# Will this change to a Trainium2 kernel pass its check?

The kernel runs 4 model parts in a row (aimv2, gmlpb, mamba370, rnnt) on the 8 cores of one Trainium2 chip. It is written with Tile and Bass and kept as a source tree under src/, which a build step joins into one file. The check builds it, runs it in the instruction-level simulator with the race detector on, and compares the outputs with a reference. The source before the change passes.

## The change

~~~diff
--- a/src/aimv2/attention.py
+++ b/src/aimv2/attention.py
@@ -105,7 +105,7 @@
         columns = vectors.turn(k, k.bank[1:3])
         lane, c = turned[2]
         lane.hold(nc.tensor, c)
-        warm(k, k.bank[3], 7)
+        warm(k, k.bank[3], 5)
         finished(k, "goff", *added[2:])
         finished(k, ["wsum", "wdiag", "prow"], (k.pe, counts[3]))
         finished(k, "wposT", *turned[2:])
--- a/src/aimv2/dense.py
+++ b/src/aimv2/dense.py
@@ -8,7 +8,7 @@
 from src.gmlpb.loads import constants
 from src.gmlpb.position import Turn, pad
 from src.mamba370 import weights
-ISSUE = {1: "down01", 2: "win1", 4: "win2", 5: "win0"}
+ISSUE = {1: "down01", 2: "win1", 4: "win2", 5: "down11"}
 def dense(k):
     nc = k.nc
     with section(k, "aimv2_dense"):
@@ -49,35 +49,31 @@
         k.dve.hold(nc.tensor, ready[-2])
         pieces = [(k.bank[0], slice(0, 384)), (k.bank[4], slice(384, 512))]
         counts = [first_sums(k, 0, bank, cols=cols, late=(gate_up.GROUPS[-1][0], ready[-1])) for bank, cols in pieces]
-        sums = gate_up.later(k, 0, (k.bank[1], k.bank[2]))
-        ready = dense_in.norm_in(k, [(lambda i=i, p=p: first_out(k, 0, *p, counts[i]), p[1]) for i, p in enumerate(pieces)], k.bank[4])
-        k.stream.issue("down10")
-        nc.scalar.preload_act_table_set(GELU)
-        left = gate_up.later_out(k, 0, (k.bank[1], k.bank[2]), sums)
         k.io[0].hold(nc.tensor, rows)
         k.io[0].hold(nc.vector, rows)
-        done = dense_in.second_half(k, ready, [k.bank[b] for b in (0, 4, 1)], left)
+        seconds = k.bank[5:8]
+        dense_in.open_second(k, seconds)
+        ready = dense_in.norm_in(k, [(lambda i=i, p=p: first_out(k, 0, *p, counts[i]), p[1]) for i, p in enumerate(pieces)], k.bank[4])
+        nc.scalar.preload_act_table_set(GELU)
+        done = dense_in.second_half(k, ready, seconds)
         nc.scalar.preload_act_table_set(LN_EXP)
         c = dense_in.norm_second(k, done)
         ready = dense_in.rstd_second(k, c)
         send = dense_in.scale_second(k, ready)
         finished(k, "gvn", (k.dve, send))
         nc.scalar.preload_act_table_set(GELU)
-        banks = [k.bank[b] for b in (3, 6, 7)]
-        k.act.hold(nc.tensor, done[0])
+        banks = [k.bank[b] for b in (3, 0, 1)]
         counts = dense_in.first_half(k, banks)
-        k.pe.hold(nc.sync, counts[-1])
-        k.stream.issue("down11")
-        k.act.hold(nc.tensor, done[2])
-        turn.tiles(k.bank[0:2], 2)
-        sums = gate_up.later(k, 1, (k.bank[2], k.bank[4]))
-        dense_in.gelu_first(k, counts, banks)
-        gelued = k.act.n
+        k.act.hold(nc.tensor, done[1])
+        turn.tiles(seconds[0:2], 2)
+        sums = gate_up.later(k, 0, (k.bank[2], k.bank[4]))
+        gelued = list(dense_in.gelu_first(k, counts, banks))
         for _ in range(2):
             turned = turn.copy(nc.vector, k.dve)
-        end = gate_up.later_out(k, 1, (k.bank[2], k.bank[4]), sums)
+        end = gate_up.later_out(k, 0, (k.bank[2], k.bank[4]), sums)
         finished(k, "wposT", turned)
-        finished(k, ["bank0", "bank1"], turned)
-        finished(k, "bank2", (k.dve, end))
-        finished(k, "bank3", (k.act, gelued))
+        for b, c in zip((3, 0, 1), gelued):
+            finished(k, f"bank{b}", (k.act, c))
+        finished(k, ["bank2", "bank4"], (k.dve, end))
+        finished(k, ["bank5", "bank6"], turned)
 
--- a/src/aimv2/gate_up.py
+++ b/src/aimv2/gate_up.py
@@ -1,10 +1,10 @@
 from src.common.dims import ABC, ACT, ALU, D, OWN
 from src.common.lanes import Ring
 AHEAD = [(0, 3), (3, 3)]
-WHOLE = [(6, 2)]
-PART = [(8, 5), (13, 5), (18, 4)]
+WHOLE = [(6, 2), (8, 2), (10, 2)]
+PART = [(12, 5), (17, 5)]
 GROUPS = AHEAD + WHOLE + PART
-LATER = [(8, 4), (12, 5), (17, 5)]
+LATER = PART
 FIRST, LAST, ALL = (0, ABC), (ABC, D), (0, OWN)
 def _weight(k, which, f):
     if f < 20:
@@ -57,8 +57,8 @@
     sg_read = {}
     for g, (f0, cnt) in enumerate(GROUPS):
         pair = banks.take(nc.tensor)
-        tokens, width = (FIRST, OWN) if g < 2 else (ALL, OWN) if g < 3 else (FIRST, ABC)
-        read = _sums(k, pair, (f0, cnt), tokens, width, g < 3)
+        tokens, width = (FIRST, OWN) if g < 2 else (ALL, OWN) if g < 5 else (FIRST, ABC)
+        read = _sums(k, pair, (f0, cnt), tokens, width, g < 5)
         sg = k[f"sg{g % 2}"][:].rearrange("p i t -> p (i t)")[:, 0:width * cnt].rearrange("p (i t) -> p i t", t=width)
         view = [p[:, 0:width * cnt].rearrange("p (i t) -> p i t", t=width) for p in pair]
         k.pe.hold(nc.scalar, read[0])
--- a/src/aimv2/project.py
+++ b/src/aimv2/project.py
@@ -39,8 +39,9 @@
         view, c = flip(k, bank, k["h2_1"][:], 128, 4)
         k.pe.hold(nc.vector, c)
         gain = column(k, "aimv2_g_m", 8)
-        for t in range(8):
-            last = nc.vector.tensor_scalar(k["h2T"][:, t, ABC:ABC + D], view[:, t % 4, D * (t // 4):D * (t // 4) + D], gain[:, t:t + 1], None, ALU.mult)
+        for n in range(2):
+            tiles = slice(4 * n, 4 * n + 4)
+            last = nc.vector.tensor_tensor(k["h2T"][:, tiles, ABC:ABC + D], view[:, :, D * n:D * n + D], gain[:, tiles].unsqueeze(2).to_broadcast([128, 4, D]), ALU.mult)
         return k.dve, k.dve(last)
     def root(self):
         k, nc, dve, st = self.k, self.k.nc, self.k.dve, self.k["stats2"]
@@ -58,9 +59,11 @@
             k.dve.hold(nc.tensor, self.scaled[n])
             view, c = flip(k, banks[n], k["h2_0"][:, 512 * n:512 * n + 512], ABC, 4)
             k.pe.hold(engine, c)
-            for t in range(4):
-                to, g = k["h2T"][:, 4 * n + t, 0:ABC], gain[:, 4 * n + t:4 * n + t + 1]
-                last = engine.activation(to, view[:, t], ACT.Copy, scale=g) if engine is nc.scalar else engine.tensor_scalar(to, view[:, t], g, None, ALU.mult)
+            if engine is nc.vector:
+                last = engine.tensor_tensor(k["h2T"][:, 4:8, 0:ABC], view, gain[:, 4:8].unsqueeze(2).to_broadcast([128, 4, ABC]), ALU.mult)
+            else:
+                for t in range(4):
+                    last = engine.activation(k["h2T"][:, t, 0:ABC], view[:, t], ACT.Copy, scale=gain[:, t:t + 1])
             out.append((lane, lane(last)))
         return out
 
--- a/src/gmlpb/dense_in.py
+++ b/src/gmlpb/dense_in.py
@@ -19,20 +19,20 @@
     dve.hold(nc.tensor, c)
     view, c = flip(k, bank, xn[:], ABC, 4)
     return flip_out(k, k["ghT"][:], view, c, column(k, "gmlpb_g_a0", 8))
-def second_half(k, ready, banks, free):
+def open_second(k, banks):
+    for j in range(3):
+        k.nc.tensor.matmul(banks[j][0:ABC, :], k["ones"][32:33, 0:ABC], k["brow"][32:33, 512 * j:512 * j + 512], start=True, stop=False)
+def second_half(k, ready, banks):
     nc, pe, act = k.nc, k.pe, k.act
     done = []
     for j in range(3):
         ps = banks[j]
         (name, c0, n), = _weight(k, HALF + 512 * j, 512)
         k.stream.ready(nc.tensor, name)
-        if j == 2:
-            k.dve.hold(nc.tensor, free)
         for kt in range(4):
             k.dve.hold(nc.tensor, ready - 3 + kt)
-            nc.tensor.matmul(ps[0:ABC, :], k["ghT"][:, kt, :], k[name][:, kt, c0:c0 + n], start=kt == 0, stop=False)
-        c = pe(nc.tensor.matmul(ps[0:ABC, :], k["ones"][32:33, 0:ABC], k["brow"][32:33, 512 * j:512 * j + 512], start=False, stop=True))
-        pe.hold(nc.scalar, c)
+            last = nc.tensor.matmul(ps[0:ABC, :], k["ghT"][:, kt, :], k[name][:, kt, c0:c0 + n], start=False, stop=kt == 3)
+        pe.hold(nc.scalar, pe(last))
         done.append(act(nc.scalar.activation(k["gv"][:, 512 * j:512 * j + 512], ps[0:ABC, :], ACT.Gelu_apprx_tanh)))
     return done
 def norm_second(k, done):
@@ -65,5 +65,5 @@
         k.pe.hold(k.nc.scalar, counts[g])
         for i in range(cnt):
             last = k.nc.scalar.activation(k["uT"][:, u0 + i, :], banks[g][:, ABC * i:ABC * i + ABC], ACT.Gelu_apprx_tanh, bias=k["ucols"][:, u0 + i:u0 + i + 1])
-        k.act(last)
+        yield k.act(last)
 
--- a/src/gmlpb/dense_out.py
+++ b/src/gmlpb/dense_out.py
@@ -1,9 +1,10 @@
 from src.aimv2 import gate_up
-from src.aimv2.down import first_out, release, rest_out, rest_sums
+from src.aimv2.down import first_out, release
 from src.common.dims import ABC, ALU, LN_EXP
-from src.common.pe import Feed, warm
+from src.common.pe import warm
 from src.common.section import behind, finished, section
 from src.mamba370.own import norm_in, turned
+from src.rnnt import drive, loop
 def dense_out(k):
     nc, pe, dve = k.nc, k.pe, k.dve
     with section(k, "gmlpb_out"):
@@ -26,14 +27,14 @@
             for t in range(4 * g, 4 * g + 4):
                 mm = nc.tensor.matmul(k.bank[5][0:ABC, :], prod[:, t, :], k[f"wout{t // 6}"][:, t % 6, :], start=False, stop=t == 11)
         c = pe(mm)
-        multiplied = gate_up.later_mul(k, 2, k.bank[0:2])
+        multiplied = gate_up.later_mul(k, 1, (k.bank[3], k.bank[0]))
         finished(k, "hid", (dve, multiplied))
         for h in range(2):
             k.stream.release(f"wout{h}", pe, c)
         pe.hold(nc.vector, c)
         added = dve(nc.vector.tensor_tensor(y[:], k.bank[5][0:ABC, :], k["y0_0"][:, 0:512], ALU.add))
         finished(k, "y1", (dve, added))
-        k.first.take(8)
+        k.first.take(9)
         sent = norm_in(k, added, k.bank[6])
         finished(k, "send4", (dve, sent))
         dve.hold(nc.tensor, multiplied)
@@ -41,15 +42,13 @@
         finished(k, "y1T", (k.act, copied))
         k.first.drain()
         summed = pe.n
-        rest = Feed(rest_sums(k, k.bank[0], 0, 8))
-        rest.drain()
         first_out(k, 1, k.bank[7], count=summed)
-        summed = pe.n
+        state = loop.first(k, k.bank[3])
+        drive.bias_columns(k)
         release(k, 0)
         last = warm(k, k.bank[4], 1, 64)
         k.pool(nc.gpsimd.memset(k["pre"][:, :, 0:4], 0.0))
-        rest_out(k, k.bank[0], summed, "x1_1")
-        finished(k, ["bank0", "bank1", "bank5", "bank6", "bank7"], (pe, summed), (dve, dve.n), (k.act, copied))
+        finished(k, ["bank0", "bank1", "bank3", "bank5", "bank6", "bank7"], (pe, summed), (dve, dve.n), (k.act, copied))
         finished(k, "bank4", (pe, last))
         behind(k)
 
--- a/src/gmlpb/spatial.py
+++ b/src/gmlpb/spatial.py
@@ -5,6 +5,7 @@
 from src.common.section import behind, finished, section
 from src.gmlpb.config import parts
 from src.mamba370.weights import tap_diagonals
+BANKS = (3, 0, 1, 2)
 def spatial(k):
     nc, pe = k.nc, k.pe
     with section(k, "gmlpb_spatial"):
@@ -12,7 +13,7 @@
         copied, started = [], False
         for q in range(2):
             for th in range(2):
-                ps = k.bank[2 * q + th]
+                ps = k.bank[BANKS[2 * q + th]]
                 for c in range(8):
                     for rows, cols in parts(q):
                         mm = nc.tensor.matmul(ps[rows, 0:384], recv[:, c, cols], wposT[:, c, 384 * th:384 * th + 384], start=c == 0, stop=c == 7)
@@ -25,15 +26,16 @@
                 copied.append((k.dve, k.dve(nc.vector.scalar_tensor_tensor(k[f"send3_{q}"][:, 4 * th:4 * th + 4, :], out, k["ucols"][:, 12 + q:13 + q], off, ALU.mult, ALU.add))))
         for q in range(2):
             finished(k, f"send3_{q}", copied[2 * q + 1])
-        for b in range(2, 4):
-            finished(k, f"bank{b}", copied[b])
+        for i in range(2, 4):
+            finished(k, f"bank{BANKS[i]}", copied[i])
         behind(k)
         k.dve.hold(nc.vector)
         tap_diagonals(k)
         k.dve.hold(nc.tensor, copied[1][1])
-        sums = gate_up.later(k, 2, k.bank[0:2])
-        gate_up.later_tanh(k, 2, k.bank[0], sums[0])
+        pair = (k.bank[3], k.bank[0])
+        sums = gate_up.later(k, 1, pair)
+        gate_up.later_tanh(k, 1, pair[0], sums[0])
         k.first = Feed(first_pieces(k, 1, k.bank[7]))
-        k.first.take(4)
+        k.first.take(3)
         finished(k, "bank7", (pe, sums[1]))
 
--- a/src/mamba370/partial.py
+++ b/src/mamba370/partial.py
@@ -14,13 +14,12 @@
         for f in range(2):
             last = g.tensor_scalar(k["mwos"][:, f], k["mwos"][:, f], column(k, "own_g_o", 2)[:, f:f + 1], None, ALU.mult)
         self.s.mark("wo", k.pool, last)
-    def product(self, t):
+    def product(self, t, f):
         k, s, nc = self.k, self.s, self.k.nc
         number, reader = BANKS[t]
         s.need(nc.tensor, "wo", reader)
-        for f in range(2):
-            s.need(nc.tensor, f"F{f}")
-            last = nc.tensor.matmul(k.bank[number][:], k["mwos"][:, f, 128 * t:128 * t + 128], k[f"send5_{f}"][:].rearrange("p c l -> p (c l)"), start=f == 0, stop=f == 1)
+        s.need(nc.tensor, f"F{f}")
+        last = nc.tensor.matmul(k.bank[number][:], k["mwos"][:, f, 128 * t:128 * t + 128], k[f"send5_{f}"][:].rearrange("p c l -> p (c l)"), start=f == 0, stop=f == 1)
         s.mark(f"Y{t}", k.pe, last)
     def out(self, t, engine, lane):
         k, s = self.k, self.s
--- a/src/mamba370/sequence.py
+++ b/src/mamba370/sequence.py
@@ -1,6 +1,5 @@
 from src.common.dims import LN_EXP
 from src.common.lanes import Steps
-from src.common.pe import warm
 from src.common.section import behind, finished, section
 from src.mamba370 import link, steps
 from src.mamba370.mix import Mix
@@ -87,12 +86,12 @@
         mix.finish(0)
         nc.scalar.preload_act_table_set(LN_EXP)
         mix.join(3)
-        s.need(nc.tensor, "behind")
-        warm(k, bank[0], 4)
+        for t in range(4):
+            part.product(t, 0)
         mix.product(3)
         mix.finish(1)
         for t in range(4):
-            part.product(t)
+            part.product(t, 1)
             part.out(t, *(act if t % 2 else dve))
         for b, name in ((1, "Uz1"), (4, "F1"), (5, "X2"), (6, "X3")):
             finished(k, f"bank{b}", s.at[name])
--- a/src/rnnt/drive.py
+++ b/src/rnnt/drive.py
@@ -4,8 +4,7 @@
 GATES = (("r", 0, 4), ("n", 2, 5), ("z", 1, 6))
 def sums(k, bank):
     return k.bank[bank][:, 0:4 * A].rearrange("p (t a) -> p t a", t=4)
-def biases(k, ready):
-    k.dve.hold(k.nc.tensor, ready)
+def biases(k):
     for _, gate, bank in GATES:
         mm(k, sums(k, bank), k["ident"][:], k["rbias"][:, 4 * gate:4 * gate + 4].unsqueeze(2).to_broadcast([128, 4, A]), True)
 def bias_columns(k):
--- a/src/rnnt/last.py
+++ b/src/rnnt/last.py
@@ -5,14 +5,12 @@
 from src.mamba370 import own
 from src.rnnt import drive, loop, mlp
 LOADS = {0: "rup0", 2: "rup1", 4: "rdn0", 6: "rdn1"}
+REST = (2, 1, 1, 1, 1, 1, 1, 2, 0, 1)
 def last(k):
     nc = k.nc
     with section(k, "last"):
-        nc.scalar.preload_act_table_set(LN_EXP)
-        drive.bias_columns(k)
-        state = loop.first(k, k.bank[5])
-        drive.biases(k, state)
-        first_n = loop.early(k, state)
+        drive.biases(k)
+        first_n = loop.early(k)
         padded = k.pool(nc.gpsimd.memset(k["trC"][:], 0.0))
         gained = own.gained(k)
         product = Feed(own.w_out(k, gained, k.bank[2]))
@@ -23,7 +21,7 @@
         ready = own.add(k, scale, k.bank[2], k.pe.n, "y2T0")
         driven = drive.drive(k, ready)
         k.pool.hold(nc.vector, padded)
-        at, rest = {}, Feed(rest_sums(k, k.bank[0], 8, 22))
+        at, rest = {}, Feed(rest_sums(k, k.bank[0], 0, 22))
         def between(i):
             if i in LOADS:
                 k.pe.hold(nc.sync)
@@ -32,11 +30,10 @@
                 at["rows"] = own.rows(k, at.get("second", ready), k.bank[2], f"y2T{i // 4}")
             if i in (1, 2):
                 at["sums"] = own.add_up(k, i - 1, k.bank[3])
-            if i:
-                rest.take(1)
-            if i == 7:
+            rest.take(REST[i])
+            if i == 9:
                 at["rest"] = k.pe.n
-                release(k, 1, 2)
+                release(k, 0, 1, 2)
             if i == 8:
                 mlp.early(k, k.dve.n)
             if i == 9:
@@ -46,7 +43,7 @@
                 own.rows_out(k, at["rows"], k.bank[2], i // 4)
             if i == 2:
                 at["second"] = own.add(k, scale, k.bank[3], at["sums"], "y2T1")
-            if i == 7:
+            if i == 9:
                 rest_out(k, k.bank[0], at["rest"], "y0_1")
         end = loop.loop(k, driven, first_n, between, after)
         nc.scalar.preload_act_table_set(LN_EXP)
--- a/src/rnnt/loop.py
+++ b/src/rnnt/loop.py
@@ -21,8 +21,7 @@
     k.pe.hold(nc.vector, c)
     dve(nc.vector.tensor_copy(k["h0T"][:], view))
     return dve(nc.vector.tensor_copy(k["state0"][:], view))
-def early(k, ready):
-    k.dve.hold(k.nc.tensor, ready)
+def early(k):
     k.stream.ready(k.nc.tensor, "rback0", "rback1")
     return {bank: _back(k, bank, gate, k["h0T"], 0) for bank, gate in BACK}[N]
 def loop(k, driven, first_n, between, after):
--- a/src/rnnt/plan.py
+++ b/src/rnnt/plan.py
@@ -3,9 +3,9 @@
 from src.common.dims import BF16, F32, SEQ
 from src.rnnt.config import DIM
 PLAN = {
-    "rbias": (W + 44160, [128, 12], BF16),
-    "h0T": (W + 44192, [128, 4, SEQ], BF16),
-    **{n: (W + 44256 + 96 * i, [128, 4, SEQ], F32) for i, n in enumerate(("state0", "state1", "rg", "zg", "ng", "rn", "rn2", "gap", "part"))},
+    "rbias": (W + 46464, [128, 12], BF16),
+    "h0T": (W + 46496, [128, 4, SEQ], BF16),
+    **{n: (W + 46560 + 96 * i, [128, 4, SEQ], F32) for i, n in enumerate(("state0", "state1", "rg", "zg", "ng", "rn", "rn2", "gap", "part"))},
     "trC": (W + 53536, [128, 4, 64], BF16),
     "bmd": (CONST + 1664, [128, DIM], BF16),
     "x3": (W + 54048, [128, 4, 64], F32),
~~~

## Review

The diff moves groups between GROUPS and LATER in gate_up.py, shifts feed counts and banks, and moves tiles in rnnt/plan.py. This look, from the names in the diff, asks where later, first_pieces, rest_sums, release, GROUPS and LATER are defined and used in src/aimv2.

~~~text
$ grep -rnE 'later|first_pieces|rest_sums|release\(|GROUPS|LATER|WHOLE|rest_out|first_out|first_sums' src/aimv2
src/aimv2/down.py:5:def first_pieces(k, n, bank, lo=0, hi=TILES, cols=slice(0, 512), late=(TILES, 0)):
src/aimv2/down.py:15:def first_sums(k, *args, **kwargs):
src/aimv2/down.py:16:    Feed(first_pieces(k, *args, **kwargs)).drain()
src/aimv2/down.py:18:def first_out(k, n, bank, cols=slice(0, 512), count=None):
src/aimv2/down.py:24:def rest_sums(k, bank, lo, hi):
src/aimv2/down.py:34:def release(k, *pieces):
src/aimv2/down.py:37:            k.stream.release(f"down{n}{j}", k.pe, k.pe.n)
src/aimv2/down.py:38:def rest_out(k, bank, count, name):
src/aimv2/project.py:28:                k.stream.release(f"wo{j}", k.pe, c)
src/aimv2/dense.py:2:from src.aimv2.down import first_out, first_sums
src/aimv2/dense.py:51:        counts = [first_sums(k, 0, bank, cols=cols, late=(gate_up.GROUPS[-1][0], ready[-1])) for bank, cols in pieces]
src/aimv2/dense.py:52:        sums = gate_up.later(k, 0, (k.bank[1], k.bank[2]))
src/aimv2/dense.py:53:        ready = dense_in.norm_in(k, [(lambda i=i, p=p: first_out(k, 0, *p, counts[i]), p[1]) for i, p in enumerate(pieces)], k.bank[4])
src/aimv2/dense.py:56:        left = gate_up.later_out(k, 0, (k.bank[1], k.bank[2]), sums)
src/aimv2/dense.py:73:        sums = gate_up.later(k, 1, (k.bank[2], k.bank[4]))
src/aimv2/dense.py:78:        end = gate_up.later_out(k, 1, (k.bank[2], k.bank[4]), sums)
src/aimv2/gate_up.py:4:WHOLE = [(6, 2)]
src/aimv2/gate_up.py:6:GROUPS = AHEAD + WHOLE + PART
src/aimv2/gate_up.py:7:LATER = [(8, 4), (12, 5), (17, 5)]
src/aimv2/gate_up.py:28:                k.stream.release(f"{m}{f // 4}", k.pe, k.pe.n)
src/aimv2/gate_up.py:30:                k.stream.release("gu5", k.pe, k.pe.n)
src/aimv2/gate_up.py:34:def later(k, g, pair):
src/aimv2/gate_up.py:35:    return _sums(k, pair, LATER[g], LAST, D)
src/aimv2/gate_up.py:37:    return bank[:, 0:D * LATER[g][1]].rearrange("p (i t) -> p i t", t=D)
src/aimv2/gate_up.py:38:def later_tanh(k, g, bank, count):
src/aimv2/gate_up.py:41:    return k.act(k.nc.scalar.activation(k["dth"][:, 0:LATER[g][1]], _tokens(g, bank), ACT.Tanh, scale=0.5))
src/aimv2/gate_up.py:42:def later_mul(k, g, pair, count=0):
src/aimv2/gate_up.py:43:    nc, (f0, cnt) = k.nc, LATER[g]
src/aimv2/gate_up.py:49:def later_out(k, g, pair, counts):
src/aimv2/gate_up.py:50:    k.act.hold(k.nc.vector, later_tanh(k, g, pair[0], counts[0]))
src/aimv2/gate_up.py:51:    return later_mul(k, g, pair, counts[1])
src/aimv2/gate_up.py:58:    for g, (f0, cnt) in enumerate(GROUPS):
src/aimv2/gate_up.py:73:    return [sg_read[g] for g in range(len(GROUPS))]
~~~

The list placed later, later_mul and GROUPS in src/aimv2/gate_up.py. This look, from those lines, asks how wide each group is in its bank, when each weight tile is released, and which counts order the sg tiles and the bank pairs.

~~~text
$ cat -n src/aimv2/gate_up.py | sed -n '1,75p'
1	from src.common.dims import ABC, ACT, ALU, D, OWN
2	from src.common.lanes import Ring
3	AHEAD = [(0, 3), (3, 3)]
4	WHOLE = [(6, 2)]
5	PART = [(8, 5), (13, 5), (18, 4)]
6	GROUPS = AHEAD + WHOLE + PART
7	LATER = [(8, 4), (12, 5), (17, 5)]
8	FIRST, LAST, ALL = (0, ABC), (ABC, D), (0, OWN)
9	def _weight(k, which, f):
10	    if f < 20:
11	        name = f"{('gate', 'up')[which]}{f // 4}"
12	        return name, k[name][:, :, 128 * (f % 4):128 * (f % 4) + 128]
13	    return "gu5", k["gu5"][:, which, :, 128 * (f - 20):128 * (f - 20) + 128]
14	def _sums(k, pair, tiles, tokens, width, free=True):
15	    (f0, cnt), (t0, n) = tiles, tokens
16	    for f in range(f0, f0 + cnt):
17	        counts = []
18	        for which in range(2):
19	            name, w = _weight(k, which, f)
20	            k.stream.ready(k.nc.tensor, name)
21	            at = width * (f - f0) + (t0 if width == OWN else 0)
22	            for kt in range(8):
23	                last = k.nc.tensor.matmul(pair[which][:, at:at + n], w[:, kt, :], k["h2T"][:, kt, t0:t0 + n], start=kt == 0, stop=kt == 7)
24	            if f == f0 + cnt - 1 or f % 4 == 3:
25	                counts.append(k.pe(last))
26	        if free and (f % 4 == 3 or f == 21):
27	            for m in ("gate", "up") if f < 20 else ():
28	                k.stream.release(f"{m}{f // 4}", k.pe, k.pe.n)
29	            if f == 21:
30	                k.stream.release("gu5", k.pe, k.pe.n)
31	    return counts
32	def ahead(k, g, pair):
33	    _sums(k, pair, AHEAD[g], LAST, OWN, False)
34	def later(k, g, pair):
35	    return _sums(k, pair, LATER[g], LAST, D)
36	def _tokens(g, bank):
37	    return bank[:, 0:D * LATER[g][1]].rearrange("p (i t) -> p i t", t=D)
38	def later_tanh(k, g, bank, count):
39	    k.pe.hold(k.nc.scalar, count)
40	    k.dve.hold(k.nc.scalar)
41	    return k.act(k.nc.scalar.activation(k["dth"][:, 0:LATER[g][1]], _tokens(g, bank), ACT.Tanh, scale=0.5))
42	def later_mul(k, g, pair, count=0):
43	    nc, (f0, cnt) = k.nc, LATER[g]
44	    part = k["dpart"][:, 0:cnt]
45	    k.dve(nc.vector.scalar_tensor_tensor(part, k["dth"][:, 0:cnt], 1.0, _tokens(g, pair[0]), ALU.add, ALU.mult))
46	    k.pe.hold(nc.vector, count)
47	    k.dve.hold(nc.vector)
48	    return k.dve(nc.vector.scalar_tensor_tensor(k["hid"][:, f0:f0 + cnt, ABC:OWN], part, 0.5, _tokens(g, pair[1]), ALU.mult, ALU.mult))
49	def later_out(k, g, pair, counts):
50	    k.act.hold(k.nc.vector, later_tanh(k, g, pair[0], counts[0]))
51	    return later_mul(k, g, pair, counts[1])
52	def gate_up(k, ready, behind):
53	    nc, act, dve, hid = k.nc, k.act, k.dve, k["hid"]
54	    banks = Ring([(k.bank[2 * i], k.bank[2 * i + 1]) for i in range(2)])
55	    for lane, c in ready:
56	        lane.hold(nc.tensor, c)
57	    sg_read = {}
58	    for g, (f0, cnt) in enumerate(GROUPS):
59	        pair = banks.take(nc.tensor)
60	        tokens, width = (FIRST, OWN) if g < 2 else (ALL, OWN) if g < 3 else (FIRST, ABC)
61	        read = _sums(k, pair, (f0, cnt), tokens, width, g < 3)
62	        sg = k[f"sg{g % 2}"][:].rearrange("p i t -> p (i t)")[:, 0:width * cnt].rearrange("p (i t) -> p i t", t=width)
63	        view = [p[:, 0:width * cnt].rearrange("p (i t) -> p i t", t=width) for p in pair]
64	        k.pe.hold(nc.scalar, read[0])
65	        if g >= 2:
66	            dve.hold(nc.scalar, sg_read[g - 2])
67	        c = act(nc.scalar.activation(sg, view[0], ACT.Silu))
68	        act.hold(nc.vector, c)
69	        k.pe.hold(nc.vector, read[1])
70	        sg_read[g] = dve(nc.vector.tensor_tensor(hid[:, f0:f0 + cnt, 0:width], sg, view[1], ALU.mult))
71	        banks.give((act, c), (dve, sg_read[g]))
72	        behind(g)
73	    return [sg_read[g] for g in range(len(GROUPS))]
~~~

GROUPS now has seven entries on a Ring of two pairs, so the last group may sit on banks 0 and 1, and the hold on ready[-2] in the dense.py hunk names another group. This look asks which bank is written next and after which hold.

~~~text
$ cat -n src/aimv2/dense.py | sed -n '11,84p'
11	ISSUE = {1: "down01", 2: "win1", 4: "win2", 5: "win0"}
12	def dense(k):
13	    nc = k.nc
14	    with section(k, "aimv2_dense"):
15	        own, turn = Own(k), Turn(k)
16	        k.stream.issue("wout0")
17	        rows = constants(k, k.io[0])
18	        own.last_sums()
19	        own.sums(0)
20	        own.last_root()
21	        c = own.sums(1)
22	        k.pe.hold(nc.sync, c)
23	        k.stream.issue("wpg")
24	        ready = [own.last_turn(k.bank[6])]
25	        own.root()
26	        turn.tiles(k.bank[4:6], 0)
27	        for lane, c in ready:
28	            lane.hold(nc.tensor, c)
29	        gate_up.ahead(k, 0, (k.bank[0], k.bank[1]))
30	        ready += own.turn((k.bank[7], k.bank[6]))
31	        gate_up.ahead(k, 1, (k.bank[2], k.bank[3]))
32	        k.stream.take(nc.vector)
33	        nc.scalar.preload_act_table_set(SILU)
34	        for _ in range(2):
35	            copied = turn.copy(nc.scalar, k.act)
36	        def behind(g):
37	            if g == 0:
38	                pad(k, nc.vector, k.dve, "wposT")
39	            if g in ISSUE:
40	                k.stream.issue(ISSUE[g])
41	            if g == 1:
42	                weights.halves(k)
43	            if 2 <= g <= 4:
44	                weights.fold(k, g - 2)
45	        ready = gate_up.gate_up(k, ready, behind)
46	        nc.scalar.preload_act_table_set(LN_EXP)
47	        k.act(nc.scalar.activation(k["hf"][:], k["spread"][:, vectors.A_LOG], ACT.Exp))
48	        copied[0].hold(nc.tensor, copied[1])
49	        k.dve.hold(nc.tensor, ready[-2])
50	        pieces = [(k.bank[0], slice(0, 384)), (k.bank[4], slice(384, 512))]
51	        counts = [first_sums(k, 0, bank, cols=cols, late=(gate_up.GROUPS[-1][0], ready[-1])) for bank, cols in pieces]
52	        sums = gate_up.later(k, 0, (k.bank[1], k.bank[2]))
53	        ready = dense_in.norm_in(k, [(lambda i=i, p=p: first_out(k, 0, *p, counts[i]), p[1]) for i, p in enumerate(pieces)], k.bank[4])
54	        k.stream.issue("down10")
55	        nc.scalar.preload_act_table_set(GELU)
56	        left = gate_up.later_out(k, 0, (k.bank[1], k.bank[2]), sums)
57	        k.io[0].hold(nc.tensor, rows)
58	        k.io[0].hold(nc.vector, rows)
59	        done = dense_in.second_half(k, ready, [k.bank[b] for b in (0, 4, 1)], left)
60	        nc.scalar.preload_act_table_set(LN_EXP)
61	        c = dense_in.norm_second(k, done)
62	        ready = dense_in.rstd_second(k, c)
63	        send = dense_in.scale_second(k, ready)
64	        finished(k, "gvn", (k.dve, send))
65	        nc.scalar.preload_act_table_set(GELU)
66	        banks = [k.bank[b] for b in (3, 6, 7)]
67	        k.act.hold(nc.tensor, done[0])
68	        counts = dense_in.first_half(k, banks)
69	        k.pe.hold(nc.sync, counts[-1])
70	        k.stream.issue("down11")
71	        k.act.hold(nc.tensor, done[2])
72	        turn.tiles(k.bank[0:2], 2)
73	        sums = gate_up.later(k, 1, (k.bank[2], k.bank[4]))
74	        dense_in.gelu_first(k, counts, banks)
75	        gelued = k.act.n
76	        for _ in range(2):
77	            turned = turn.copy(nc.vector, k.dve)
78	        end = gate_up.later_out(k, 1, (k.bank[2], k.bank[4]), sums)
79	        finished(k, "wposT", turned)
80	        finished(k, ["bank0", "bank1"], turned)
81	        finished(k, "bank2", (k.dve, end))
82	        finished(k, "bank3", (k.act, gelued))
~~~

The look at gate_up.py left the late argument of first_pieces and the accumulation order open, as the dense.py hunk passes GROUPS[-1][0] to it. This look asks which hid tiles are read, in what order, and what each waits for.

~~~text
$ cat -n src/aimv2/down.py | sed -n '1,50p'
1	from src.common.dims import ABC, ALU, D
2	from src.common.pe import Feed
3	from src.common.section import finished
4	TILES = 22
5	def first_pieces(k, n, bank, lo=0, hi=TILES, cols=slice(0, 512), late=(TILES, 0)):
6	    nc = k.nc
7	    for f in range(lo, hi):
8	        if f == late[0]:
9	            k.dve.hold(nc.tensor, late[1])
10	        k.stream.ready(nc.tensor, f"down{n}{f // 8}")
11	        last = nc.tensor.matmul(bank[0:ABC, cols], k["hid"][:, f, 0:ABC], k[f"down{n}{f // 8}"][:, f % 8, cols], start=f == lo, stop=f == hi - 1)
12	        if f == hi - 1:
13	            k.pe(last)
14	        yield
15	def first_sums(k, *args, **kwargs):
16	    Feed(first_pieces(k, *args, **kwargs)).drain()
17	    return k.pe.n
18	def first_out(k, n, bank, cols=slice(0, 512), count=None):
19	    k.pe.hold(k.nc.vector, count)
20	    place = slice(512 * n + cols.start, 512 * n + cols.stop)
21	    c = k.dve(k.nc.vector.tensor_tensor(k["y0_0"][:, place], bank[0:ABC, cols], k["x1_0"][:, place], ALU.add))
22	    finished(k, "y0_0", (k.dve, c))
23	    return c
24	def rest_sums(k, bank, lo, hi):
25	    nc = k.nc
26	    for f in range(lo, hi):
27	        for n in range(2):
28	            k.stream.ready(nc.tensor, f"down{n}{f // 8}")
29	            last = nc.tensor.matmul(bank[D * n:D * n + D, :], k["hid"][:, f, ABC:ABC + D], k[f"down{n}{f // 8}"][:, f % 8, :], start=f == lo, stop=f == hi - 1)
30	        if f == hi - 1:
31	            k.pe(last)
32	        if f % 2:
33	            yield
34	def release(k, *pieces):
35	    for j in pieces:
36	        for n in range(2):
37	            k.stream.release(f"down{n}{j}", k.pe, k.pe.n)
38	def rest_out(k, bank, count, name):
39	    k.pe.hold(k.nc.vector, count)
40	    finished(k, name, (k.dve, k.dve(k.nc.vector.tensor_tensor(k[name][:], bank[:], k["x1_1"][:], ALU.add))))
~~~

The gate_up.py lines use Ring, take and give, with Ring imported from src/common/lanes.py. This look asks how take picks a pair and which counts it holds, and what hold with no count waits for.

~~~text
$ cat -n src/common/lanes.py | sed -n '1,70p'
1	class Lane:
2	    def __init__(self, tc, name):
3	        self.sem, self.n, self.seen = tc.alloc_semaphore(name), 0, {}
4	    def restart(self):
5	        self.n, self.seen = 0, {}
6	    def __call__(self, inst, by=1):
7	        inst.then_inc(self.sem, by)
8	        self.n += by
9	        return self.n
10	    def dma(self, inst):
11	        return self(inst, 16)
12	    def hold(self, engine, count=None):
13	        count = self.n if count is None else count
14	        if count > self.seen.get(engine.engine, 0):
15	            engine.wait_ge(self.sem, count)
16	            self.seen[engine.engine] = count
17	class Ring:
18	    def __init__(self, items):
19	        self.items, self.turn = list(items), -1
20	        self.credit = [None] * len(self.items)
21	    def take(self, *engines):
22	        self.turn += 1
23	        credit = self.credit[self.turn % len(self.items)]
24	        for lane, count in credit or ():
25	            for engine in engines:
26	                lane.hold(engine, count)
27	        return self.items[self.turn % len(self.items)]
28	    def give(self, *credit):
29	        self.credit[self.turn % len(self.items)] = credit
30	class Steps:
31	    def __init__(self, k):
32	        self.k, self.at, self.reader = k, {}, {}
33	    def need(self, engine, *names):
34	        for name in names:
35	            lane, count = self.at[name]
36	            lane.hold(engine, count)
37	    def mark(self, name, lane, inst):
38	        self.at[name] = (lane, lane(inst))
39	    def take(self, engine, buffer, reader):
40	        if buffer in self.reader:
41	            self.need(engine, self.reader[buffer])
42	        self.reader[buffer] = reader
~~~

With seven GROUPS the last pair is banks 0 and 1, while the lane hold on sg_read[5] reaches group 5 on banks 2 and 3 and not group 6; bank 0 is a likely race. Open: Stream issue order after the ISSUE edit, memory of the moved plan.py tiles, and bank ends. This look asks where loads are issued, placed and released.

~~~text
$ grep -rnE 'stream\.(issue|take|release)|def (issue|ready|release|section|behind|finished)|class .*Stream|"down|win0|W \+ 4[4-7]|Stream\(' src
src/main.py:25:    k.stream = Stream(k, schedule.LOADS, schedule.SLOT)
src/aimv2/down.py:10:        k.stream.ready(nc.tensor, f"down{n}{f // 8}")
src/aimv2/down.py:11:        last = nc.tensor.matmul(bank[0:ABC, cols], k["hid"][:, f, 0:ABC], k[f"down{n}{f // 8}"][:, f % 8, cols], start=f == lo, stop=f == hi - 1)
src/aimv2/down.py:28:            k.stream.ready(nc.tensor, f"down{n}{f // 8}")
src/aimv2/down.py:29:            last = nc.tensor.matmul(bank[D * n:D * n + D, :], k["hid"][:, f, ABC:ABC + D], k[f"down{n}{f // 8}"][:, f % 8, :], start=f == lo, stop=f == hi - 1)
src/aimv2/down.py:34:def release(k, *pieces):
src/aimv2/down.py:37:            k.stream.release(f"down{n}{j}", k.pe, k.pe.n)
src/aimv2/project.py:28:                k.stream.release(f"wo{j}", k.pe, c)
src/aimv2/plan.py:18:    **{f"xt{i}": (W + 45056 + 2048 * i, [128, DIM], BF16) for i in range(TILES)},
src/aimv2/plan.py:20:    "diag": (W + 47104, [128, 4, 128], BF16),
src/aimv2/dense.py:11:ISSUE = {1: "down01", 2: "win1", 4: "win2", 5: "win0"}
src/aimv2/dense.py:16:        k.stream.issue("wout0")
src/aimv2/dense.py:23:        k.stream.issue("wpg")
src/aimv2/dense.py:32:        k.stream.take(nc.vector)
src/aimv2/dense.py:36:        def behind(g):
src/aimv2/dense.py:40:                k.stream.issue(ISSUE[g])
src/aimv2/dense.py:54:        k.stream.issue("down10")
src/aimv2/dense.py:70:        k.stream.issue("down11")
src/aimv2/attention.py:43:        k.stream.issue("gate4")
src/aimv2/attention.py:96:        k.stream.issue("gu5")
src/aimv2/loads.py:14:DOWN = [[(f"down{n}{j}", [128, 8, 512], _down(n, j, cnt)) for j, cnt in enumerate((8, 8, 6))] for n in range(2)]
src/aimv2/gate_up.py:28:                k.stream.release(f"{m}{f // 4}", k.pe, k.pe.n)
src/aimv2/gate_up.py:30:                k.stream.release("gu5", k.pe, k.pe.n)
src/common/section.py:3:def section(k, name):
src/common/section.py:18:def finished(k, names, *at):
src/common/section.py:25:def behind(k):
src/common/stream.py:4:class Stream:
src/common/stream.py:25:    def issue(self, upto):
src/common/stream.py:34:    def ready(self, engine, *names):
src/common/stream.py:38:    def release(self, name, lane, count, last=True):
src/gmlpb/dense_in.py:61:        k.stream.release(f"win{j}", pe, pe.n)
src/gmlpb/plan.py:13:    "brow": (W + 47872, [128, HALF], BF16),
src/gmlpb/dense_out.py:25:                k.stream.issue("down12")
src/gmlpb/dense_out.py:32:            k.stream.release(f"wout{h}", pe, c)
src/gmlpb/offset.py:18:        k.stream.release(f"wp{h}", k.pool, c)
src/gmlpb/position.py:14:            k.stream.release(name, k.pool, c)
src/gmlpb/spatial.py:22:                        k.stream.issue("wout1")
src/mamba370/link.py:15:def behind(k, s):
src/mamba370/sequence.py:19:        k.stream.issue("rin1")
src/mamba370/sequence.py:71:        k.stream.release("wf", k.pe, k.pe.n)
(52 lines in all)
~~~

The list named src/common/stream.py:4 for Stream but did not show the order of LOADS or the place of the plan.py tiles. This look asks how issue walks the loads, what it asserts, and where it waits for a slot.

~~~text
$ cat -n src/common/stream.py | sed -n '1,60p'
1	from src.common.arena import RING, SLOT, SLOTS
2	from src.common.lanes import Lane
3	from src.common.section import finished
4	class Stream:
5	    def __init__(self, k, loads, slots):
6	        self.k, self.loads, self.next = k, loads, 0
7	        self.lane = [Lane(k.tc, f"slot{s}") for s in range(SLOTS + 1)]
8	        self.slot = {load[0]: s for load, s in zip(loads, slots, strict=True)}
9	        self.holder, self.freed = {}, set()
10	        self.credit, self.arrival = {}, {}
11	        k.lanes += self.lane
12	        k.loose |= set(self.lane)
13	    def restart(self):
14	        self.credit, self.arrival = {}, {}
15	    def take(self, engine):
16	        name, shape, _ = self.loads[self.next]
17	        s = self.slot[name]
18	        old = self.holder.get(s)
19	        assert old is None or old in self.freed, f"{name} would overwrite {old}, which is still in use"
20	        for lane, count in self.credit.pop(s, ()):
21	            lane.hold(engine, count)
22	        self.holder[s] = name
23	        self.next += 1
24	        return self.k.place(name, RING + SLOT * s, shape)
25	    def issue(self, upto):
26	        k = self.k
27	        while upto not in self.holder.values() or self.holder[self.slot[upto]] != upto:
28	            name, _, parts = self.loads[self.next]
29	            t, lane = self.take(k.nc.sync), self.lane[self.slot[name]]
30	            for where, src in parts(k):
31	                lane.dma(k.nc.sync.dma_start(out=t[where], in_=src))
32	            self.arrival[name] = lane.n
33	            finished(k, name, (lane, lane.n))
34	    def ready(self, engine, *names):
35	        for name in names:
36	            if name in self.arrival:
37	                self.lane[self.slot[name]].hold(engine, self.arrival[name])
38	    def release(self, name, lane, count, last=True):
39	        s = self.slot[name]
40	        arrived = [(self.lane[s], self.arrival[name])] if name in self.arrival else []
41	        finished(self.k, name, *arrived, (lane, count))
42	        if last:
43	            self.credit[s] = ((lane, count),)
44	            self.freed.add(name)
~~~

The list named Stream(k, schedule.LOADS, schedule.SLOT) at src/main.py:25 without the order in it. This look asks in which order the weights are listed and which slot each one has.

~~~text
$ grep -rnE . src/schedule.py
1:from src.aimv2 import loads as aimv2_loads
2:from src.aimv2.attention import attention
3:from src.aimv2.dense import dense
4:from src.common import exchange, outputs
5:from src.common.dims import ABC
6:from src.gmlpb import loads as gmlpb_loads
7:from src.gmlpb.dense_out import dense_out
8:from src.gmlpb.spatial import spatial
9:from src.mamba370 import loads as mamba_loads
10:from src.mamba370.sequence import sequence
11:from src.rnnt.last import last
12:from src.rnnt import loads as rnnt_loads
13:LOADS = [*gmlpb_loads.POSITION, *aimv2_loads.FIRST, mamba_loads.W_IN[0], gmlpb_loads.W_OUT[0], *mamba_loads.W_IN[1:], *aimv2_loads.DOWN[0],
14:         *gmlpb_loads.W_IN, *aimv2_loads.DOWN[1][:2], gmlpb_loads.W_OUT[1], aimv2_loads.DOWN[1][2], mamba_loads.W_OUT[2], *mamba_loads.W_OUT[:2], *rnnt_loads.GATES[2:],
15:         *rnnt_loads.GATES[:2], *rnnt_loads.DENSE]
16:SLOT = [*range(14), 1,
17:        0, 14, 2, 3,
18:        4, 5, 6,
19:        7, 0, 2,
20:        8, 9,
21:        10, 11,
22:        0, 13, 12,
23:        2, 7, 1, 14,
24:        10, 3, 4, 8, 0]
25:def run(k):
26:    attention(k)
27:    turn = "R e S t -> S e R t"
28:    exchange.send(k, (k["recv1a"][:], k["send1a"][:], turn), (k["recv1b"][:], k["send1b"][:], turn))
29:    dense(k)
30:    exchange.send(k, (k["recv2"][0:ABC], k["gvn"][:].rearrange("p (s f) -> p s f", s=8), "R t S f -> S t R f"))
31:    spatial(k)
32:    exchange.send(k, *[(k[f"recv3_{q}"][:], k[f"send3_{q}"][:], "R f S t -> S f R t") for q in range(2)])
33:    dense_out(k)
34:    exchange.send(k, (k["recv4"][:], k["send4"][:], "R p q l -> S p R q l"))
35:    arrived = k.nc.gpsimd.tensor_copy(k["ghalf"][0:1, 0:1], k["recv4"][0:1, 0, 0, 0:1])
36:    early = outputs.gather_early(k, arrived)
37:    sequence(k)
38:    exchange.send(k, *[(k[f"recv5_{f}"][:], k[f"send5_{f}"][:], "R p S l -> S p R l") for f in range(2)])
39:    arrived = k.nc.gpsimd.tensor_copy(k["ghalf"][0:1, 1:2], k["recv5_1"][0:1, 0, 0:1])
40:    with k.tc.issue_after(arrived.ins):
(44 lines in all)
~~~

The list named section, finished and behind in src/common/section.py without their bodies, and the diff renames the banks passed to finished. This look asks whether tiles in a section get automatic waits and what a finished name releases.

~~~text
$ cat -n src/common/section.py | sed -n '1,40p'
1	from contextlib import contextmanager
2	@contextmanager
3	def section(k, name):
4	    for lane in k.lanes:
5	        lane.restart()
6	    k.stream.restart()
7	    k.used, k.early, done = {}, {}, {}
8	    with k.tc.tile_critical(name=name, done=done):
9	        yield
10	        ends = [(lane, lane.n) for lane in k.lanes if lane.n and lane not in k.loose]
11	        for tensor_name, tensor in k.used.items():
12	            for lane, count in k.early.get(tensor_name, ends):
13	                done.setdefault((lane.sem, count), []).append(tensor[:])
14	        for lane in k.lanes:
15	            if lane.n:
16	                done.setdefault((lane.sem, lane.n), [])
17	    k.used = None
18	def finished(k, names, *at):
19	    last = {}
20	    for lane, count in at:
21	        last[lane] = max(count, last.get(lane, 0))
22	    at = tuple(last.items())
23	    for n in [names] if isinstance(names, str) else names:
24	        k.early[n] = at
25	def behind(k):
26	    t = k["scrap"]
27	    k.dve(k.nc.vector.memset(t[0:1, 0:1], 0.0))
28	    k.act(k.nc.scalar.copy(t[32:33, 0:1], k["eps"][32:33, :]))
29	    if k.pool.n:
30	        k.pool.hold(k.nc.gpsimd)
31	        k.pool(k.nc.gpsimd.memset(t[64:65, 0:1], 0.0))
~~~

Section.py showed a tile_critical block without added waits; schedule.py gave down10 and down11 slots 8 and 9. Automatic waits inside are thus likely absent. Open is the memory of rbias, h0T and state0, moved to W + 46464 onward. This look asks what mamba370 places near it.

~~~text
$ grep -rnE 'W \+' src/mamba370
src/mamba370/plan.py:6:    "dtap": (W + 41856, [128, 16, 128], BF16),
src/mamba370/plan.py:7:    "dskip": (W + 45952, [128, 2, 128], BF16),
src/mamba370/plan.py:8:    "hn": (W + 16896, [AB, 512], BF16),
src/mamba370/plan.py:9:    "mjunk": (W + 17920, [AB, 512], BF16),
src/mamba370/plan.py:10:    "send4": (W + 18944, [128, 4, AB], BF16),
src/mamba370/plan.py:11:    "mstats": (W + 64896, [128, 8], F32),
src/mamba370/plan.py:13:    "mhT": (W + 20448, [128, 4, T], BF16),
src/mamba370/plan.py:14:    "pre": (W + 24544, [128, 4, 516], BF16),
src/mamba370/plan.py:15:    "u": (W + 28672, [128, 4, T], BF16),
src/mamba370/plan.py:16:    "zs": (W + 9728, [128, 2, T], BF16),
src/mamba370/plan.py:20:    "run3": (W + 47872, [12, T], BF16),
src/mamba370/plan.py:21:    "runc": (W + 51968, [128, 4, 4], F32),
src/mamba370/plan.py:22:    "dtc": (W + 52032, [128, 4, 4], F32),
src/mamba370/plan.py:23:    "vd": (W + 52096, [128, 4, 4, 64], BF16),
src/mamba370/plan.py:24:    "gt": (W + 54144, [128, 1280], BF16),
src/mamba370/plan.py:25:    "fd0": (W + 56704, [128, 1280], BF16),
src/mamba370/plan.py:26:    "fd1": (W + 16896, [128, 1280], BF16),
src/mamba370/plan.py:27:    "lt0": (W + 59264, [128, 1280], BF16),
src/mamba370/plan.py:28:    "lt1": (W + 61824, [128, 1280], BF16),
src/mamba370/plan.py:29:    "dg0": (W + 6144, [128, 4, 128], F32),
src/mamba370/plan.py:30:    "dg1": (W + 49920, [128, 4, 128], F32),
src/mamba370/plan.py:32:    "th1": (W + 1024, [128, T], BF16),
src/mamba370/plan.py:33:    "th2": (W + 2048, [128, T], BF16),
src/mamba370/plan.py:34:    "th3": (W + 3072, [128, T], BF16),
src/mamba370/plan.py:40:    "sendb_1": (W + 2048, [128, CORES, 2, AB], BF16),
src/mamba370/plan.py:43:    "gfull": (W + 20480, [128, 2, CORES, AB], BF16),
src/mamba370/plan.py:44:    "mg": (W + 24576, [128, 2, CORES, AB], BF16),
src/mamba370/plan.py:45:    "sq": (W + 26624, [128, 2, CORES, AB], BF16),
src/mamba370/plan.py:46:    "y2": (W + 22528, [AB, DIM], BF16),
src/mamba370/plan.py:47:    "y1T": (W + 19712, [128, 4, AB], BF16),
src/mamba370/plan.py:48:    "mrs": (W + 6144, [128, AB], F32),
src/mamba370/plan.py:49:    "mpart": (W + 6400, [128, 4, AB], F32),
src/mamba370/plan.py:50:    "y2T0": (W + 7424, [128, 4, AB], BF16),
src/mamba370/plan.py:51:    "y2T1": (W + 8192, [128, 4, AB], BF16),
~~~

Schedule.py named aimv2_loads.FIRST but not its order, and take in stream.py asserts that the old holder is freed. This look asks which weights hold slots 8 and 9 when down10 and down11 are issued after group 5.

~~~text
$ cat -n src/aimv2/loads.py | sed -n '1,40p'
1	import concourse.bass as bass
2	from src.common.dims import A, AB, ABC, B, C, D
3	ALL = slice(None)
4	def _cols(name, lo, n, k0=0, k1=1024):
5	    return lambda k: [(ALL, k.ins[name][k0:k1, lo:lo + n].rearrange("(k p) n -> p k n", p=128))]
6	def _two(lo, n):
7	    return lambda k: [((ALL, i), k.ins[f"aimv2_w_{m}"][:, lo:lo + n].rearrange("(k p) n -> p k n", p=128)) for i, m in enumerate(("gate", "up"))]
8	def _down(n, j, cnt):
9	    return lambda k: [((ALL, slice(0, cnt)), k.ins["aimv2_w_down"][1024 * j:1024 * j + 128 * cnt, 512 * n:512 * n + 512].rearrange("(k p) n -> p k n", p=128))]
10	FIRST = [(f"wo{j}", [128, 4, 1024], _cols("aimv2_w_o", 0, 1024, 512 * j, 512 * j + 512)) for j in range(2)]
11	for _j in range(5):
12	    FIRST += [(f"{m}{_j}", [128, 8, 512], _cols(f"aimv2_w_{m}", 512 * _j, 512)) for m in ("gate", "up")]
13	FIRST += [("gu5", [128, 2, 8, 256], _two(2560, 256))]
14	DOWN = [[(f"down{n}{j}", [128, 8, 512], _down(n, j, cnt)) for j, cnt in enumerate((8, 8, 6))] for n in range(2)]
15	def x_tile(k, i):
16	    k.io[i].dma(k.nc.sync.dma_start(out=k[f"xt{i}"][:], in_=k.ins["aimv2_x"][128 * i:128 * i + 128, :]))
17	def gain(k, lane):
18	    lane.dma(k.nc.sync.dma_start(out=k["garows"][:], in_=k.ins["aimv2_g_a"].rearrange("(p k) -> p k", k=8)))
19	def qkv_weight(k, n, lane):
20	    lane.dma(k.nc.sync.dma_start(out=k["wqkv"][:, "qkv".index(n)], in_=k.ins[f"aimv2_w_{n}"].rearrange("(p k) n -> p k n", k=8)))
21	def own_rows(k, lane, pid):
22	    nc, x, abc, d = k.nc, k.ins["aimv2_x"], k["xo_0"], k["xo_1"]
23	    lane.dma(nc.gpsimd.dma_start(out=abc[0:A, :], in_=x[0:480, :].rearrange("(i r) f -> i r f", i=10)[:, bass.ds(pid * 6, 6), :]))
24	    for out, lo, hi, n in ((abc[A:AB, :], 480, 512, B), (abc[AB:ABC, :], 512, 768, C)):
25	        lane.dma(nc.gpsimd.dma_start(out=out, in_=x[lo:hi, :][bass.ds(pid * n, n), :]))
26	    for n in range(2):
27	        lane.dma(nc.gpsimd.dma_start(out=d[D * n:D * n + D, :], in_=x[768:1280, 512 * n:512 * n + 512][bass.ds(pid * D, D), :]))
28	    return lane.n
~~~

Behind in dense.py calls weights.fold and weights.halves between the groups, and nothing read yet shows whether they put a wait on the tensor queue. This look asks which engines fold uses and what it holds.

~~~text
$ cat -n src/mamba370/weights.py | sed -n '1,60p'
1	from src.common.dims import ALU
2	from src.common.vectors import SKIP, column
3	def halves(k):
4	    taps = column(k, "taps", 16)
5	    k.dve.hold(k.nc.vector)
6	    k.dve(k.nc.vector.tensor_scalar(taps, taps, 0.5, None, ALU.mult))
7	    k.dve(k.nc.vector.tensor_scalar(k["ghalf"][:], column(k, "mamba370_g_a", 8)[:, 4:8], 0.5, None, ALU.mult))
8	def fold(k, part):
9	    nc, dve, wf, cols = k.nc, k.dve, k["wf"], column(k, "mamba370_g_a", 8)
10	    name, src, n = ("wpg", k["wpg"], 260) if part == 2 else ("wzv", k["wzv"][:, part], 256)
11	    k.stream.ready(nc.vector, name)
12	    lo, g, half = 256 * part, k["ghalf"][:] if part == 0 else cols[:, 4:8], (0.5, ALU.mult) if part == 0 else (None,)
13	    for kt in range(4):
14	        last = nc.vector.tensor_scalar(wf[:, kt, lo:lo + n], src[:, kt, 0:n], cols[:, kt:kt + 1], half[0], ALU.mult, *half[1:])
15	    dve(last)
16	    dve.hold(nc.vector)
17	    for kt in range(4):
18	        last = nc.vector.scalar_tensor_tensor(wf[:, kt, lo:lo + n], src[:, kt + 4, 0:n], g[:, kt:kt + 1], wf[:, kt, lo:lo + n], ALU.mult, ALU.add)
19	    k.stream.release(name, dve, dve(last), last=part > 0)
20	def tap_diagonals(k):
21	    nc = k.nc
22	    for j in range(16):
23	        last = nc.vector.tensor_scalar(k["dtap"][:, j, :], k["ident"][:], column(k, "taps", 16)[:, j:j + 1], None, ALU.mult)
24	    for f in range(2):
25	        last = nc.vector.tensor_scalar(k["dskip"][:, f, :], k["ident"][:], k["spread"][:, SKIP][:, f:f + 1], None, ALU.mult)
26	    k.dve(last)
~~~

Mamba370/plan.py shows dskip ending at W + 46464 (45952 + 128 x 2 x 2 bytes) and run3 at W + 47872; gate_up.py releases gate2 and up2 at f = 11. Fold puts no tensor wait. The question for the check: does the last group's Silu on bank 0 collide with the first down product?

## Verdict

1. The change makes GROUPS seven entries instead of six (gate_up.py:4-6); Ring still alternates two bank pairs (gate_up.py:54, lanes.py:22-27).
2. Before, group 4 used banks 0 and 1 and group 5 banks 2 and 3. dense.py:49 held the tensor engine for ready[-2], group 4's vector product, so bank 0 was free for first_sums.
3. Now group 5 has banks 2 and 3 and group 6 banks 0 and 1. ready[-2] is sg_read[5], which says nothing of group 6's reads of bank 0. ready[-1] is held only at f == GROUPS[-1][0], now 17 (down.py:8-9). The products f = 0 to 16 write bank 0, rows 0:ABC, columns 0:384, with start at f = 0, while group 6's Silu on the scalar engine reads bank 0 (gate_up.py:67).
4. The copied hold at dense.py:48 dates from before gate_up; weights.fold adds no tensor wait; stream.ready waits for loads; section.py:8 opens a tile_critical, which likely adds no waits between its instructions. Nothing read orders step 3.
5. down10 and down11 after group 5: slots 8 and 9 are likely gate2 and up2, released at f = 11 in group 4 (gate_up.py:26-28). Likely closed.
6. rbias, h0T and state0 lie in W + 46464 to 46656, between dskip's end and run3 at 47872; closed for the mamba370 plan, other plans not fully read.
7. Still open: the section ends of the renamed banks, the W_IN releases, the rnnt order without its holds, and the partial products on banks in sequence. Step 3 weighs most: data race.

Forecast: data race.

## The check

~~~text
tile_stack_aimv2_gmlpb_mamba370_rnnt.py: 52 modules, 2240 lines
E   concourse.bass_interp.WorkerRaceCondition: Worker process crashed during simulation: 1 (exit code 1), 2 (exit code 1), 3 (exit code 1), 4 (exit code 1), 5 (exit code 1), 6 (exit code 1), 7 (exit code 1), 8 (exit code 1)
E   Worker 1 raised bass_rust.PsumBankConflict: PSUM bank conflict (core 0): PE WRITE(bank0) and the earlier Activation READ(bank0) both use PSUM bank 0, partitions 0-31, and nothing orders them: the earlier instruction is Activation instruction #103 and engine PE is only synchronized with Activation instructions through #102. Two engines may not access one 2048-byte PSUM bank within the same 32-partition quadrant at the same time, reads included and whether or not their bytes overlap (here partitions 0-127 on Activation and 0-95 on PE): the bank is one single-ported RAM per partition and the hardware does not arbitrate. On trn2 the NEFF runs to completion and NRT reports TRAINIUM_NC_ERROR_TYPE_PSUM_COLLISION (NRT_EXEC_COMPLETED_WITH_ERR, code 1004), a colliding read can return corrupted data and a colliding Activation or DVE write is mostly dropped; measured for every pairing of a PE write, an Activation read or write and a DVE read or write in one block, clean across quadrants and across banks. Order the two with a semaphore wait, or put them on different banks. (neuron-cc's schedu
E   Prior Instruction I-2007 : ACT Activation wait:S[dve]>=97 out=[dt.bfloat16@timed_kernel/sg0_1600_set:[[480, 128], [1, 480]]] in=[dt.float32@bank0_set:[[512, 128], [1, 480]], 0, 1, 0] func=ActivationFunctionType.Silu  update:S[act]++1 layer=timed_kernel
E   Current Instruction I-2016 :  PE Matmult wait:S[slot4]>=32 out=[dt.float32@bank0_set:[[512, 96], [1, 384]]] in=[dt.bfloat16@timed_kernel/down00_1662_set:[[4096, 128], [1, 384]], dt.bfloat16@timed_kernel/hid_1549_set:[[3520, 128], [1, 96]]] start_tensor_calc=True stop_tensor_calc=False tile_size=(128, 128) tile_position=(0, 0)  layer=timed_kernel
E   Prior READ AP: PhysicalAccessPattern(ap=[[512, 128], [1, 480]], offset=0, dtype=dt.float32, dynamic_ap_info=None, memref='bank0', memsetref='bank0_set', shape_register=None, bass_ap=None)
E   Current WRITE AP: PhysicalAccessPattern(ap=[[512, 96], [1, 384]], offset=0, dtype=dt.float32, dynamic_ap_info=None, memref='bank0', memsetref='bank0_set', shape_register=None, bass_ap=None)
E   Prior Instruction Traceback:
E     File "test_sim_stack_aimv2_gmlpb_mamba370_rnnt.py", line 1161, in test_tile_stack_aimv2_gmlpb_mamba370_rnnt
E       _rtest()
E     File "test_sim_stack_aimv2_gmlpb_mamba370_rnnt.py", line 867, in test_tile_stack_aimv2_gmlpb_mamba370_rnnt
E       _ret = tile_stack_aimv2_gmlpb_mamba370_rnnt_kernel(tc, ins, outs)
E     File "src/main.py:26, in tile_stack_aimv2_gmlpb_mamba370_rnnt_kernel
E       schedule__run(k)
E     File "src/schedule.py:29, in schedule__run
E       aimv2_dense__dense(k)
E     File "src/aimv2/dense.py:45, in aimv2_dense__dense
E       ready = aimv2_gate_up__gate_up(k, ready, behind)
E     File "src/aimv2/gate_up.py:67, in aimv2_gate_up__gate_up
E       c = act(nc.scalar.activation(sg, view[0], common_dims__ACT.Silu))
E   Current Instruction Traceback:
E     File "test_sim_stack_aimv2_gmlpb_mamba370_rnnt.py", line 1161, in test_tile_stack_aimv2_gmlpb_mamba370_rnnt
E       _rtest()
E     File "test_sim_stack_aimv2_gmlpb_mamba370_rnnt.py", line 867, in test_tile_stack_aimv2_gmlpb_mamba370_rnnt
E       _ret = tile_stack_aimv2_gmlpb_mamba370_rnnt_kernel(tc, ins, outs)
E     File "src/main.py:26, in tile_stack_aimv2_gmlpb_mamba370_rnnt_kernel
E       schedule__run(k)
E     File "src/schedule.py:29, in schedule__run
E       aimv2_dense__dense(k)
E     File "src/aimv2/dense.py:51, in aimv2_dense__dense
E       counts = [aimv2_down__first_sums(k, 0, bank, cols=cols, late=(aimv2_gate_up__GROUPS[-1][0], ready[-1])) for bank, cols in pieces]
E     File "src/aimv2/down.py:16, in aimv2_down__first_sums
E       common_pe__Feed(aimv2_down__first_pieces(k, *args, **kwargs)).drain()
E     File "src/common/pe.py:35, in drain
E       while self.take():
E     File "src/common/pe.py:27, in take
E       next(self.queue[0])
E     File "src/aimv2/down.py:11, in aimv2_down__first_pieces
E       last = nc.tensor.matmul(bank[0:common_dims__ABC, cols], k["hid"][:, f, 0:common_dims__ABC], k[f"down{n}{f // 8}"][:, f % 8, cols], start=f == lo, stop=f == hi - 1)
E   (The other workers' errors are in this exception's `raised`, and on stderr.)
1 failed
~~~

## Finding the cause

The run shows a PSUM conflict on bank 0: the matmul of down.py:11 against the Silu of gate_up.py:67. If the wide piece moved to bank 2, its reader must end before later writes there. This look asks how norm_in orders the pieces and the tensor engine.

~~~text
$ cat -n src/gmlpb/dense_in.py | sed -n '1,69p'
1	from src.common.dims import ABC, ACT, ALU
2	from src.common.pe import flip, flip_out
3	from src.common.norms import moments, rstd
4	from src.common.vectors import column
5	from src.gmlpb.config import DIM, HALF, U_GROUPS, features
6	def _weight(k, f, n):
7	    out = []
8	    while n:
9	        step = min(n, 1024 - f % 1024)
10	        out.append((f"win{f // 1024}", f % 1024, step))
11	        f, n = f + step, n - step
12	    return out
13	def norm_in(k, pieces, bank):
14	    nc, dve, act = k.nc, k.dve, k.act
15	    x, st, xn = k["y0_0"], k["gstats"], k["gxn"]
16	    c = moments(k, st[:, 0:2], st[:, 8:20], ((dve, add(), x[:, cols]) for add, cols in pieces))
17	    act.hold(nc.vector, rstd(k, st[:, 2:3], st[:, 1:2], [(dve, c)]))
18	    c = dve(nc.vector.tensor_scalar(xn[:], x[:, 0:DIM], st[:, 0:1], st[:, 2:3], ALU.subtract, ALU.mult))
19	    dve.hold(nc.tensor, c)
20	    view, c = flip(k, bank, xn[:], ABC, 4)
21	    return flip_out(k, k["ghT"][:], view, c, column(k, "gmlpb_g_a0", 8))
22	def open_second(k, banks):
23	    for j in range(3):
24	        k.nc.tensor.matmul(banks[j][0:ABC, :], k["ones"][32:33, 0:ABC], k["brow"][32:33, 512 * j:512 * j + 512], start=True, stop=False)
25	def second_half(k, ready, banks):
26	    nc, pe, act = k.nc, k.pe, k.act
27	    done = []
28	    for j in range(3):
29	        ps = banks[j]
30	        (name, c0, n), = _weight(k, HALF + 512 * j, 512)
31	        k.stream.ready(nc.tensor, name)
32	        for kt in range(4):
33	            k.dve.hold(nc.tensor, ready - 3 + kt)
34	            last = nc.tensor.matmul(ps[0:ABC, :], k["ghT"][:, kt, :], k[name][:, kt, c0:c0 + n], start=False, stop=kt == 3)
35	        pe.hold(nc.scalar, pe(last))
36	        done.append(act(nc.scalar.activation(k["gv"][:, 512 * j:512 * j + 512], ps[0:ABC, :], ACT.Gelu_apprx_tanh)))
37	    return done
38	def norm_second(k, done):
39	    st = k["gstats"]
40	    return moments(k, st[:, 0:2], st[:, 8:26], ((k.act, done[j], k["gv"][:, 512 * j:512 * j + 512]) for j in range(3)))
41	def rstd_second(k, ready):
42	    st = k["gstats"]
43	    return rstd(k, st[:, 2:3], st[:, 1:2], [(k.dve, ready)])
44	def scale_second(k, ready):
45	    st = k["gstats"]
46	    k.act.hold(k.nc.vector, ready)
47	    return k.dve(k.nc.vector.tensor_scalar(k["gvn"][:], k["gv"][:], st[:, 0:1], st[:, 2:3], ALU.subtract, ALU.mult))
48	def first_half(k, banks):
49	    nc, pe, out = k.nc, k.pe, []
50	    for g, (u0, cnt) in enumerate(U_GROUPS):
51	        for i in range(cnt):
52	            pieces = [w for f, n in features(u0 + i) for w in _weight(k, f, n)]
53	            k.stream.ready(nc.tensor, *[name for name, *_ in pieces])
54	            for kt in range(4):
55	                lo = 0
56	                for name, c0, n in pieces:
57	                    last = nc.tensor.matmul(banks[g][lo:lo + n, ABC * i:ABC * i + ABC], k[name][:, kt, c0:c0 + n], k["ghT"][:, kt, :], start=kt == 0, stop=kt == 3)
58	                    lo += n
59	        out.append(pe(last))
60	    for j in range(3):
61	        k.stream.release(f"win{j}", pe, pe.n)
62	    return out
63	def gelu_first(k, counts, banks):
64	    for g, (u0, cnt) in enumerate(U_GROUPS):
65	        k.pe.hold(k.nc.scalar, counts[g])
66	        for i in range(cnt):
67	            last = k.nc.scalar.activation(k["uT"][:, u0 + i, :], banks[g][:, ABC * i:ABC * i + ABC], ACT.Gelu_apprx_tanh, bias=k["ucols"][:, u0 + i:u0 + i + 1])
68	        yield k.act(last)
~~~

Beside norm_in, the changed dense.py decides who writes banks 2, 0 and 1 after the first sums. This look asks for the present lines 45 to 80, to see each later writer of those banks and the holds before it.

~~~text
$ cat -n src/aimv2/dense.py | sed -n '45,80p'
45	        ready = gate_up.gate_up(k, ready, behind)
46	        nc.scalar.preload_act_table_set(LN_EXP)
47	        k.act(nc.scalar.activation(k["hf"][:], k["spread"][:, vectors.A_LOG], ACT.Exp))
48	        copied[0].hold(nc.tensor, copied[1])
49	        k.dve.hold(nc.tensor, ready[-2])
50	        pieces = [(k.bank[0], slice(0, 384)), (k.bank[4], slice(384, 512))]
51	        counts = [first_sums(k, 0, bank, cols=cols, late=(gate_up.GROUPS[-1][0], ready[-1])) for bank, cols in pieces]
52	        k.io[0].hold(nc.tensor, rows)
53	        k.io[0].hold(nc.vector, rows)
54	        seconds = k.bank[5:8]
55	        dense_in.open_second(k, seconds)
56	        ready = dense_in.norm_in(k, [(lambda i=i, p=p: first_out(k, 0, *p, counts[i]), p[1]) for i, p in enumerate(pieces)], k.bank[4])
57	        nc.scalar.preload_act_table_set(GELU)
58	        done = dense_in.second_half(k, ready, seconds)
59	        nc.scalar.preload_act_table_set(LN_EXP)
60	        c = dense_in.norm_second(k, done)
61	        ready = dense_in.rstd_second(k, c)
62	        send = dense_in.scale_second(k, ready)
63	        finished(k, "gvn", (k.dve, send))
64	        nc.scalar.preload_act_table_set(GELU)
65	        banks = [k.bank[b] for b in (3, 0, 1)]
66	        counts = dense_in.first_half(k, banks)
67	        k.act.hold(nc.tensor, done[1])
68	        turn.tiles(seconds[0:2], 2)
69	        sums = gate_up.later(k, 0, (k.bank[2], k.bank[4]))
70	        gelued = list(dense_in.gelu_first(k, counts, banks))
71	        for _ in range(2):
72	            turned = turn.copy(nc.vector, k.dve)
73	        end = gate_up.later_out(k, 0, (k.bank[2], k.bank[4]), sums)
74	        finished(k, "wposT", turned)
75	        for b, c in zip((3, 0, 1), gelued):
76	            finished(k, f"bank{b}", (k.act, c))
77	        finished(k, ["bank2", "bank4"], (k.dve, end))
78	        finished(k, ["bank5", "bank6"], turned)
~~~

Dense_in.py shows first_out's addition before the normalisation whose ghT result second_half waits for (lines 16 to 33), so bank 2 is read out before gate_up.later writes it at dense.py:69. The question: does the kernel pass with the wide piece in bank 2?

The message names a tensor-engine write to bank 0 (down.py:11, from dense.py:51) not ordered after the scalar engine's Silu read (gate_up.py:67). In the new gate_up.py WHOLE has three groups instead of one and PART two instead of three, which makes seven groups over a Ring of two pairs. Group 5 takes banks 2 and 3, and group 6 takes banks 0 and 1. dense.py:49 holds the tensor engine for ready[-2], now group 5's vector product, which follows its Silu and frees bank 2. The vector product of group 6 is awaited only at f = 17 (down.py:8-9). dense.py:50 still places the 384-column piece in bank 0, so its product f = 0 starts while group 6's Silu may be reading. Bank 2 is the matching free bank for that piece, and keeps the overlap with group 6.

~~~diff
--- a/src/aimv2/dense.py
+++ b/src/aimv2/dense.py
@@ -47,7 +47,7 @@
         k.act(nc.scalar.activation(k["hf"][:], k["spread"][:, vectors.A_LOG], ACT.Exp))
         copied[0].hold(nc.tensor, copied[1])
         k.dve.hold(nc.tensor, ready[-2])
-        pieces = [(k.bank[0], slice(0, 384)), (k.bank[4], slice(384, 512))]
+        pieces = [(k.bank[2], slice(0, 384)), (k.bank[4], slice(384, 512))]
         counts = [first_sums(k, 0, bank, cols=cols, late=(gate_up.GROUPS[-1][0], ready[-1])) for bank, cols in pieces]
         k.io[0].hold(nc.tensor, rows)
         k.io[0].hold(nc.vector, rows)
~~~

The conflict on bank 0 should vanish, since the hold at dense.py:49 covers bank 2 and the f = 17 hold frees banks 0 and 1 before first_half. The whole check likely passes; the least-read parts are the section ends and the rnnt and sequence changes.

~~~text
tile_stack_aimv2_gmlpb_mamba370_rnnt.py: 52 modules, 2240 lines
E   concourse.bass_interp.WorkerRaceCondition: Worker process crashed during simulation: 1 (exit code 1), 2 (exit code 1), 3 (exit code 1), 4 (exit code 1), 5 (exit code 1), 6 (exit code 1), 7 (exit code 1), 8 (exit code 1)
E   Worker 1 raised bass_rust.RaceCondition: Single-core race (core 0)
E   WRITE(timed_kernel/rup1_4299) without proper synchronization with prior op READ(timed_kernel/down00_1662) which is PE instruction #1819, but this WRITE is only synchronized with PE instructions through #1810. The current op is SDMA packets on HWDGE queue of SP (qSPDynamicHW) engines 0,1,2,3,4,5,6,7,8,9,10,11,12,13,14,15 (#85 on engine 0).
E   Prior Instruction I-4312 :  PE Matmult out=[dt.float32@bank0_set:[[512, 64], [1, 512]]] in=[dt.bfloat16@timed_kernel/down00_1662_set+3072:[[4096, 128], [1, 512]], dt.bfloat16@timed_kernel/hid_1549_set+1056:[[3520, 128], [1, 64]]] start_tensor_calc=False stop_tensor_calc=False tile_size=(128, 64) tile_position=(0, 0)  layer=timed_kernel
E   Current Instruction I-4300 :  SP DMACopy wait:S[slot4]>=32 out=[dt.bfloat16@timed_kernel/rup1_4299_set:[[4096, 128], [1024, 4], [1, 256]]] in=[dt.bfloat16@rnnt_w_mup_set+1024:[[2048, 128], [262144, 4], [1, 256]]] queue=qSPDynamicHW mode=Copy oob_is_err=True cce_op=AluOpType.bypass single_packet=False ant_dge_precooked=True  update:S[slot4]+=16 layer=timed_kernel
E   Prior READ AP: PhysicalAccessPattern(ap=[[4096, 128], [1, 512]], offset=3072, dtype=dt.bfloat16, dynamic_ap_info=None, memref='timed_kernel/down00_1662', memsetref='timed_kernel/down00_1662_set', shape_register=None, bass_ap=None)
E   Current WRITE AP: PhysicalAccessPattern(ap=[[4096, 128], [1024, 4], [1, 256]], offset=0, dtype=dt.bfloat16, dynamic_ap_info=None, memref='timed_kernel/rup1_4299', memsetref='timed_kernel/rup1_4299_set', shape_register=None, bass_ap=None)
E   Shadow view of prior READ:2472
E   Shadow view of current WRITE:2474
E   Prior Instruction Traceback:
E     File "test_sim_stack_aimv2_gmlpb_mamba370_rnnt.py", line 1161, in test_tile_stack_aimv2_gmlpb_mamba370_rnnt
E       _rtest()
E     File "test_sim_stack_aimv2_gmlpb_mamba370_rnnt.py", line 867, in test_tile_stack_aimv2_gmlpb_mamba370_rnnt
E       _ret = tile_stack_aimv2_gmlpb_mamba370_rnnt_kernel(tc, ins, outs)
E     File "src/main.py:26, in tile_stack_aimv2_gmlpb_mamba370_rnnt_kernel
E       schedule__run(k)
E     File "src/schedule.py:43, in schedule__run
E       rnnt_last__last(k)
E     File "src/rnnt/last.py:48, in rnnt_last__last
E       end = rnnt_loop__loop(k, driven, first_n, between, after)
E     File "src/rnnt/loop.py:56, in rnnt_loop__loop
E       between(i)
E     File "src/rnnt/last.py:33, in between
E       rest.take(rnnt_last__REST[i])
E     File "src/common/pe.py:27, in take
E       next(self.queue[0])
E     File "src/aimv2/down.py:29, in aimv2_down__rest_sums
E       last = nc.tensor.matmul(bank[common_dims__D * n:common_dims__D * n + common_dims__D, :], k["hid"][:, f, common_dims__ABC:common_dims__ABC + common_dims__D], k[f"down{n}{f // 8}"][:, f % 8, :], start=f == lo, stop=f == hi - 1)
E   Current Instruction Traceback:
E     File "test_sim_stack_aimv2_gmlpb_mamba370_rnnt.py", line 1161, in test_tile_stack_aimv2_gmlpb_mamba370_rnnt
E       _rtest()
E     File "test_sim_stack_aimv2_gmlpb_mamba370_rnnt.py", line 867, in test_tile_stack_aimv2_gmlpb_mamba370_rnnt
E       _ret = tile_stack_aimv2_gmlpb_mamba370_rnnt_kernel(tc, ins, outs)
E     File "src/main.py:26, in tile_stack_aimv2_gmlpb_mamba370_rnnt_kernel
E       schedule__run(k)
E     File "src/schedule.py:43, in schedule__run
E       rnnt_last__last(k)
E     File "src/rnnt/last.py:48, in rnnt_last__last
E       end = rnnt_loop__loop(k, driven, first_n, between, after)
E     File "src/rnnt/loop.py:56, in rnnt_loop__loop
...
E     File "src/common/stream.py:31, in issue
E       lane.dma(k.nc.sync.dma_start(out=t[where], in_=src))
E   caused by RuntimeError: in instruction I-4300: OpDebugInfo(OpDebugInfoData { op_name: None, tensorizer_id: None, filename: Some("tile_stack_aimv2_gmlpb_mamba370_rnnt.py"), lineno: Some(274), bass_funcname: Some("common_stream__Stream.issue"), kernel_name: Some("test_tile_stack_aimv2_gmlpb_mamba370_rnnt:timed_kernel"), 
E   (The other workers' errors are in this exception's `raised`, and on stderr.)
1 failed
~~~

The bank 0 conflict is gone. Now the rup1 load overwrites down00 in slot 4 while rest_sums still reads it in last. dense_out releases piece 0 though its rest_sums was removed there. This look asks how often REST takes f steps before each load.

~~~text
$ cat -n src/rnnt/last.py | sed -n '1,70p'
1	from src.aimv2.down import release, rest_out, rest_sums
2	from src.common.dims import LN_EXP, SIGMOID
3	from src.common.pe import Feed, warm
4	from src.common.section import behind, finished, section
5	from src.mamba370 import own
6	from src.rnnt import drive, loop, mlp
7	LOADS = {0: "rup0", 2: "rup1", 4: "rdn0", 6: "rdn1"}
8	REST = (2, 1, 1, 1, 1, 1, 1, 2, 0, 1)
9	def last(k):
10	    nc = k.nc
11	    with section(k, "last"):
12	        drive.biases(k)
13	        first_n = loop.early(k)
14	        padded = k.pool(nc.gpsimd.memset(k["trC"][:], 0.0))
15	        gained = own.gained(k)
16	        product = Feed(own.w_out(k, gained, k.bank[2]))
17	        product.take()
18	        scale = own.scale(k, gained, k.bank[3])
19	        product.drain()
20	        nc.scalar.preload_act_table_set(SIGMOID)
21	        ready = own.add(k, scale, k.bank[2], k.pe.n, "y2T0")
22	        driven = drive.drive(k, ready)
23	        k.pool.hold(nc.vector, padded)
24	        at, rest = {}, Feed(rest_sums(k, k.bank[0], 0, 22))
25	        def between(i):
26	            if i in LOADS:
27	                k.pe.hold(nc.sync)
28	                k.stream.issue(LOADS[i])
29	            if i in (0, 4):
30	                at["rows"] = own.rows(k, at.get("second", ready), k.bank[2], f"y2T{i // 4}")
31	            if i in (1, 2):
32	                at["sums"] = own.add_up(k, i - 1, k.bank[3])
33	            rest.take(REST[i])
34	            if i == 9:
35	                at["rest"] = k.pe.n
36	                release(k, 0, 1, 2)
37	            if i == 8:
38	                mlp.early(k, k.dve.n)
39	            if i == 9:
40	                warm(k, k.bank[2], 2)
41	        def after(i):
42	            if i in (0, 4):
43	                own.rows_out(k, at["rows"], k.bank[2], i // 4)
44	            if i == 2:
45	                at["second"] = own.add(k, scale, k.bank[3], at["sums"], "y2T1")
46	            if i == 9:
47	                rest_out(k, k.bank[0], at["rest"], "y0_1")
48	        end = loop.loop(k, driven, first_n, between, after)
49	        nc.scalar.preload_act_table_set(LN_EXP)
50	        end = mlp.mlp(k, end)
51	        finished(k, "y3", (k.dve, end))
52	        behind(k)
~~~

Schedule.py gives the rnnt DENSE loads slots 10, 3, 4, 8 and 0, and DENSE comes from src/rnnt. This look asks which name gets which slot, and where each is first read, to see which loads reuse the down slots 4, 5, 6, 8, 9 and 11.

~~~text
$ grep -rnE 'rup|rdn|rback|rin|DENSE|GATES|W_OUT|wo[0-9]' src/rnnt
src/rnnt/drive.py:4:GATES = (("r", 0, 4), ("n", 2, 5), ("z", 1, 6))
src/rnnt/drive.py:8:    for _, gate, bank in GATES:
src/rnnt/drive.py:14:    k.stream.ready(nc.tensor, "rin0", "rin1")
src/rnnt/drive.py:17:    for name, gate, bank in GATES:
src/rnnt/drive.py:21:                last = mm(k, out[:, t], k[f"rin{kt // 2}"][:, kt % 2, gate, 128 * t:128 * t + 128], xT[:, kt, 0:A], False, kt == 3)
src/rnnt/drive.py:24:        k.stream.release(f"rin{h}", pe, pe.n)
src/rnnt/last.py:7:LOADS = {0: "rup0", 2: "rup1", 4: "rdn0", 6: "rdn1"}
src/rnnt/loop.py:16:            last = mm(k, out[:, t], k[f"rback{kt // 2}"][:, kt % 2, gate, 128 * t:128 * t + 128], state[:, kt, :], bank == N and t == kt == 0, kt == 3)
src/rnnt/loop.py:25:    k.stream.ready(k.nc.tensor, "rback0", "rback1")
src/rnnt/loop.py:59:        k.stream.release(f"rback{h}", pe, pe.n)
src/rnnt/mlp.py:61:    k.stream.ready(nc.tensor, "rup0", "rup1", "rdn0", "rdn1")
src/rnnt/mlp.py:69:                last = nc.tensor.matmul(bank[:, 64 * i:64 * i + 64], k[f"rup{f // 8}"][:, kt, 128 * (f % 8):128 * (f % 8) + 128], k["rhT"][:, kt], start=kt == 0, stop=kt == 3)
src/rnnt/mlp.py:92:            last = _rows(k, j, slice(0, 256), k["rhid"][:, f, :], k[f"rdn{f // 8}"][:, f % 8, 256 * j:256 * j + 256], False, f == 15)
src/rnnt/mlp.py:94:    for name in ("rwo", "rup0", "rup1", "rdn0", "rdn1"):
src/rnnt/loads.py:6:GATES = [(f"rin{h}", [128, 2, 3, 512], _gates("rnnt_w_in", h)) for h in range(2)]
src/rnnt/loads.py:7:GATES += [(f"rback{h}", [128, 2, 3, 512], _gates("rnnt_w_back", h)) for h in range(2)]
src/rnnt/loads.py:8:DENSE = [("rwo", [128, 4, 512], _plain("rnnt_w_o", 0, 512, 0, 512))]
src/rnnt/loads.py:9:DENSE += [(f"rup{h}", [128, 4, 1024], _plain("rnnt_w_mup", 1024 * h, 1024, 0, 512)) for h in range(2)]
src/rnnt/loads.py:10:DENSE += [(f"rdn{h}", [128, 8, 512], _plain("rnnt_w_mdown", 0, 512, 1024 * h, 1024 * h + 1024)) for h in range(2)]
~~~

The traceback runs through the call of between at rnnt/loop.py:56, and the load waits on tensor counts at last.py:27. This look asks where between is called in each step and what each step needs, so a later load can be placed.

~~~text
$ cat -n src/rnnt/loop.py | sed -n '1,80p'
1	from src.common.dims import ACT, ALU, SEQ, STEPS
2	from src.common.pe import flip, mm
3	from src.rnnt import drive
4	R, N, Z, DRIVE_N = 4, 1, 6, 5
5	BACK = ((R, 0), (N, 2), (Z, 1))
6	def _sums(k, bank, i):
7	    if bank == N:
8	        return k.bank[N][:, 0:4 * SEQ].rearrange("p (t b) -> p t b", t=4)
9	    return _slot(drive.sums(k, bank), i)
10	def _slot(t, i):
11	    return t[:, :, SEQ * i:SEQ * i + SEQ]
12	def _back(k, bank, gate, state, i):
13	    out = _sums(k, bank, i)
14	    for t in range(4):
15	        for kt in range(4):
16	            last = mm(k, out[:, t], k[f"rback{kt // 2}"][:, kt % 2, gate, 128 * t:128 * t + 128], state[:, kt, :], bank == N and t == kt == 0, kt == 3)
17	    return k.pe(last)
18	def first(k, bank):
19	    nc, dve = k.nc, k.dve
20	    view, c = flip(k, bank, k["h0"][:], SEQ, 4)
21	    k.pe.hold(nc.vector, c)
22	    dve(nc.vector.tensor_copy(k["h0T"][:], view))
23	    return dve(nc.vector.tensor_copy(k["state0"][:], view))
24	def early(k):
25	    k.stream.ready(k.nc.tensor, "rback0", "rback1")
26	    return {bank: _back(k, bank, gate, k["h0T"], 0) for bank, gate in BACK}[N]
27	def loop(k, driven, first_n, between, after):
28	    nc, pe, act, dve = k.nc, k.pe, k.act, k.dve
29	    rg, zg, ng, rn, rn2, gap, part = (k[n] for n in ("rg", "zg", "ng", "rn", "rn2", "gap", "part"))
30	    done, moved = {R: driven["r"], N: max(first_n, driven["n"]), Z: driven["z"]}, 0
31	    for i in range(STEPS):
32	        old, new = k[f"state{i % 2}"], k[f"state{1 - i % 2}"]
33	        if i:
34	            dve.hold(nc.tensor, moved)
35	            done = {bank: _back(k, bank, gate, _slot(k["trC"], i - 1), i) for bank, gate in BACK}
36	        pe.hold(nc.scalar, done[R])
37	        c = act(nc.scalar.activation(rg[:], _sums(k, R, i), ACT.Sigmoid))
38	        act.hold(nc.vector, c)
39	        pe.hold(nc.vector, done[N])
40	        dve(nc.vector.tensor_tensor(rn[:], rg[:], _sums(k, N, i), ALU.mult))
41	        dve.hold(nc.vector)
42	        c = dve(nc.vector.tensor_tensor(rn2[:], rn[:], _sums(k, DRIVE_N, i), ALU.add))
43	        dve.hold(nc.scalar, c)
44	        c = act(nc.scalar.activation(ng[:], rn2[:], ACT.Tanh))
45	        pe.hold(nc.scalar, done[Z])
46	        read = act(nc.scalar.activation(zg[:], _sums(k, Z, i), ACT.Sigmoid))
47	        act.hold(nc.vector, c)
48	        dve(nc.vector.tensor_tensor(gap[:], old[:], ng[:], ALU.subtract))
49	        act.hold(nc.vector, read)
50	        dve.hold(nc.vector)
51	        dve(nc.vector.tensor_tensor(part[:], zg[:], gap[:], ALU.mult))
52	        dve.hold(nc.vector)
53	        moved = dve(nc.vector.tensor_tensor(_slot(k["trC"], i), ng[:], part[:], ALU.add))
54	        if i + 1 < STEPS:
55	            dve(nc.vector.tensor_tensor(new[:], ng[:], part[:], ALU.add))
56	        between(i)
57	        after(i)
58	    for h in range(2):
59	        k.stream.release(f"rback{h}", pe, pe.n)
60	    return moved
~~~

The early release of piece 0 stands in dense_out in the diff, beside the removed rest_sums. This look asks for the present lines around it and whether anything else there depends on the release.

~~~text
$ cat -n src/gmlpb/dense_out.py | sed -n '10,55p'
10	    with section(k, "gmlpb_out"):
11	        nc.scalar.preload_act_table_set(LN_EXP)
12	        prod, y = k["prod"], k["y1"]
13	        u, row = k["uT"], slice(96, 97)
14	        k.stream.ready(nc.tensor, "wout0", "wout1")
15	        nc.tensor.matmul(k.bank[5][0:ABC, :], k["ones"][row, 0:ABC], k["brow"][row, 0:512], start=True, stop=False)
16	        for g in range(3):
17	            tiles = slice(4 * g, 4 * g + 4)
18	            if g < 2:
19	                dve.hold(nc.tensor, dve(nc.vector.tensor_tensor(prod[:, tiles], k["recv3_0"][:, tiles], u[:, tiles], ALU.mult)))
20	            else:
21	                for i in range(2):
22	                    half = slice(64 * i, 64 * i + 64)
23	                    dve.hold(nc.tensor, dve(nc.vector.tensor_tensor(prod[half, tiles], k["recv3_1"][half].rearrange("p (j i) t -> p i j t", i=2)[:, i], u[half, tiles], ALU.mult)))
24	            if g == 0:
25	                dve.hold(nc.sync)
26	                k.stream.issue("down12")
27	            for t in range(4 * g, 4 * g + 4):
28	                mm = nc.tensor.matmul(k.bank[5][0:ABC, :], prod[:, t, :], k[f"wout{t // 6}"][:, t % 6, :], start=False, stop=t == 11)
29	        c = pe(mm)
30	        multiplied = gate_up.later_mul(k, 1, (k.bank[3], k.bank[0]))
31	        finished(k, "hid", (dve, multiplied))
32	        for h in range(2):
33	            k.stream.release(f"wout{h}", pe, c)
34	        pe.hold(nc.vector, c)
35	        added = dve(nc.vector.tensor_tensor(y[:], k.bank[5][0:ABC, :], k["y0_0"][:, 0:512], ALU.add))
36	        finished(k, "y1", (dve, added))
37	        k.first.take(9)
38	        sent = norm_in(k, added, k.bank[6])
39	        finished(k, "send4", (dve, sent))
40	        dve.hold(nc.tensor, multiplied)
41	        copied = turned(k, added, k.bank[1])
42	        finished(k, "y1T", (k.act, copied))
43	        k.first.drain()
44	        summed = pe.n
45	        first_out(k, 1, k.bank[7], count=summed)
46	        state = loop.first(k, k.bank[3])
47	        drive.bias_columns(k)
48	        release(k, 0)
49	        last = warm(k, k.bank[4], 1, 64)
50	        k.pool(nc.gpsimd.memset(k["pre"][:, :, 0:4], 0.0))
51	        finished(k, ["bank0", "bank1", "bank3", "bank5", "bank6", "bank7"], (pe, summed), (dve, dve.n), (k.act, copied))
52	        finished(k, "bank4", (pe, last))
53	        behind(k)
~~~

LOADS issues rup1 at i = 2, before take, when REST has given 2 + 1 pieces, f = 0 to 5. Down00 ends at f = 7, the fourth piece, later in i = 2. The question: does a release and load at i = 3 pass?

The message names the rup1 load (slot 4, issued through last.py:28) overwriting down00, which the tensor engine still reads at down.py:29. The change moved rest_sums f = 0 to 7 from dense_out.py to last.py:24, but dense_out.py:48 still frees piece 0. LOADS issues rup1 at i = 2. One piece covers two f, so down00 and down10 are read out at the fourth; REST gives 2 + 1 + 1 by the end of between(2), after the load. At i = 3 the _back products of loop.py:35 stand behind those reads and carry counts, so the hold at last.py:27 covers them. Slot 8, down10 under rdn0, is loaded at i = 4, also afterwards. The patch moves the release to i = 3 too and puts it before the load, because take asserts that the holder is freed.

~~~diff
--- a/src/gmlpb/dense_out.py
+++ b/src/gmlpb/dense_out.py
@@ -1,5 +1,5 @@
 from src.aimv2 import gate_up
-from src.aimv2.down import first_out, release
+from src.aimv2.down import first_out
 from src.common.dims import ABC, ALU, LN_EXP
 from src.common.pe import warm
 from src.common.section import behind, finished, section
@@ -45,7 +45,6 @@
         first_out(k, 1, k.bank[7], count=summed)
         state = loop.first(k, k.bank[3])
         drive.bias_columns(k)
-        release(k, 0)
         last = warm(k, k.bank[4], 1, 64)
         k.pool(nc.gpsimd.memset(k["pre"][:, :, 0:4], 0.0))
         finished(k, ["bank0", "bank1", "bank3", "bank5", "bank6", "bank7"], (pe, summed), (dve, dve.n), (k.act, copied))
--- a/src/rnnt/last.py
+++ b/src/rnnt/last.py
@@ -4,7 +4,7 @@
 from src.common.section import behind, finished, section
 from src.mamba370 import own
 from src.rnnt import drive, loop, mlp
-LOADS = {0: "rup0", 2: "rup1", 4: "rdn0", 6: "rdn1"}
+LOADS = {0: "rup0", 3: "rup1", 4: "rdn0", 6: "rdn1"}
 REST = (2, 1, 1, 1, 1, 1, 1, 2, 0, 1)
 def last(k):
     nc = k.nc
@@ -23,6 +23,8 @@
         k.pool.hold(nc.vector, padded)
         at, rest = {}, Feed(rest_sums(k, k.bank[0], 0, 22))
         def between(i):
+            if i == 3:
+                release(k, 0)
             if i in LOADS:
                 k.pe.hold(nc.sync)
                 k.stream.issue(LOADS[i])
@@ -33,7 +35,7 @@
             rest.take(REST[i])
             if i == 9:
                 at["rest"] = k.pe.n
-                release(k, 0, 1, 2)
+                release(k, 1, 2)
             if i == 8:
                 mlp.early(k, k.dve.n)
             if i == 9:
~~~

The race between the rup1 load and the down00 read should vanish, and the later rdn0 load over down10 should be ordered too. The kernel likely passes; a remaining risk is the tile release order in the last section.

~~~text
tile_stack_aimv2_gmlpb_mamba370_rnnt.py: 52 modules, 2241 lines
Relative error of output 0 in the simulator: 3.594e-03
Relative error of output 1 in the simulator: 5.473e-03
Relative error of output 2 in the simulator: 7.301e-03
Relative error of output 3 in the simulator: 8.547e-03
1 passed
~~~

The fix was run again with one part left out at a time (lines of the changed kernel):
- src/aimv2/dense.py:50: needed; without it: E   concourse.bass_interp.WorkerRaceCondition: Worker process crashed during simulation: 1 (exit code 1), 2 (exit code 1), 3 (exit code 1), 4 (exit code 1), 5 (exit code 1), 6 (exit code 1), 7 (exit c
- src/gmlpb/dense_out.py:2: not needed, the check passes without it.
- src/gmlpb/dense_out.py:48: not needed, the check passes without it.
- src/rnnt/last.py:7: needed; without it: E   concourse.bass_interp.WorkerRaceCondition: Worker process crashed during simulation: 1 (exit code 1), 2 (exit code 1), 3 (exit code 1), 4 (exit code 1), 5 (exit code 1), 6 (exit code 1), 7 (exit c
- src/rnnt/last.py:26: not needed, the check passes without it.
- src/rnnt/last.py:36: not needed, the check passes without it.

What is left of the fix, which passes:

~~~diff
--- a/src/aimv2/dense.py
+++ b/src/aimv2/dense.py
@@ -47,7 +47,7 @@
         k.act(nc.scalar.activation(k["hf"][:], k["spread"][:, vectors.A_LOG], ACT.Exp))
         copied[0].hold(nc.tensor, copied[1])
         k.dve.hold(nc.tensor, ready[-2])
-        pieces = [(k.bank[0], slice(0, 384)), (k.bank[4], slice(384, 512))]
+        pieces = [(k.bank[2], slice(0, 384)), (k.bank[4], slice(384, 512))]
         counts = [first_sums(k, 0, bank, cols=cols, late=(gate_up.GROUPS[-1][0], ready[-1])) for bank, cols in pieces]
         k.io[0].hold(nc.tensor, rows)
         k.io[0].hold(nc.vector, rows)
--- a/src/rnnt/last.py
+++ b/src/rnnt/last.py
@@ -4,7 +4,7 @@
 from src.common.section import behind, finished, section
 from src.mamba370 import own
 from src.rnnt import drive, loop, mlp
-LOADS = {0: "rup0", 2: "rup1", 4: "rdn0", 6: "rdn1"}
+LOADS = {0: "rup0", 3: "rup1", 4: "rdn0", 6: "rdn1"}
 REST = (2, 1, 1, 1, 1, 1, 1, 2, 0, 1)
 def last(k):
     nc = k.nc
~~~

## Why

With seven GROUPS, group 6 sits on banks 0 and 1, while the hold at dense.py:49 reaches only to group 5's vector product. The first down product wrote bank 0 unordered after group 6's Silu; the first run reported this, and with the piece in bank 2 the next run no longer did. Separately, rest_sums for f = 0 to 7 moved into src/rnnt/last.py, so the rup1 load at i = 2 came before the last reads of down00 in slot 4. Loading at i = 3 passed, also with the release left in dense_out. The first try slipped in expecting the whole check to pass: it left the slot 4 race. In these runs a bank or slot raced when the wait before its reuse stopped short of its last reader, and held when the wait covered that reader.

Read before the verdict: src/aimv2/gate_up.py:1-75, src/aimv2/dense.py:11-84, src/aimv2/down.py:1-50, src/common/lanes.py:1-70, src/common/stream.py:1-60, src/common/section.py:1-40, src/aimv2/loads.py:1-40, src/mamba370/weights.py:1-60.
